# Will this change to a Trainium2 kernel pass its check?

The kernel runs 3 model parts in a row (ditl, santa, persimmon) on the 8 cores of one Trainium2 chip. It is written with Tile and Bass and kept as a source tree under src/, which a build step joins into one file. The check builds it, runs it in the instruction-level simulator with the race detector on, and compares the outputs with a reference. The source before the change passes.

## The change

~~~diff
--- a/src/ditl/ffn.py
+++ b/src/ditl/ffn.py
@@ -1,14 +1,16 @@
-from src.common import bias
+from src.common import bias, norm
 from src.common.section import section
 from src.common.types import ACT
 from src.ditl import out
 from src.santa import fold
+def hidden(m):
+    return [getattr(m, f"hid{i}") for i in range(4)]
 def up(env, m):
     nc, a = env.nc, env.arena
     with section(env, "a_up") as s:
         freed = []
         for j in range(8):
-            ps, w = a.bank(4 + j % 4), env.stream.get(f"a_up{j}")
+            ps, w, hid = a.bank(4 + j % 4), env.stream.get(f"a_up{j}"), hidden(m)[j // 2]
             if j >= 4:
                 nc.tensor.wait_ge(s.act.sem, freed[j - 4])
             for i in range(4):
@@ -18,25 +20,31 @@
             s.free(s.pe, w)
             for i in range(4):
                 n = 4 * j + i
-                s.act.up(nc.scalar.activation(m.hid[:, n, :], ps[:, i * 128 : (i + 1) * 128], ACT.Gelu_apprx_tanh, bias=m.bmod[:, 48 + n : 49 + n]))
+                s.act.up(nc.scalar.activation(hid[:, n % 8, :], ps[:, i * 128 : (i + 1) * 128], ACT.Gelu_apprx_tanh, bias=m.bmod[:, 48 + n : 49 + n]))
             freed.append(s.act.n)
-        s.free(s.pe, m.h2, *a.banks(4, 5, 6, 7))
-        s.free(s.act, m.hid, m.bmod, *a.banks(4, 5, 6, 7))
+            if j >= 4:
+                s.free(s.act, *a.banks(4 + j % 4))
+            if j % 2:
+                s.free(s.act, hid)
+        s.free(s.pe, m.h2)
+        s.free(s.act, m.bmod)
 def down(env, m):
-    nc, a, c = env.nc, env.arena, env.consts
+    nc, a, c, work = env.nc, env.arena, env.consts, env.santa.work
     fold.weights(env, env.santa)
     with section(env, "a_down", 1) as s:
-        for nb in range(2):
-            bias.start(nc, a.bank(nb), c.ones, m.brow, 1, slice(nb * 512, (nb + 1) * 512))
-        for k in range(32):
-            w = env.stream.get(f"a_down{k // 4}")
-            for nb in range(2):
-                last = nc.tensor.matmul(a.bank(nb), m.hid[:, k, :], w[:, k % 4, nb * 512 : (nb + 1) * 512], start=False, stop=k == 31)
-            if k % 4 == 3:
+        for i, cols in enumerate(out.PARTS):
+            bank = a.bank(i)[:, 0 : cols.stop - cols.start]
+            bias.start(nc, bank, c.ones, m.brow, 1, cols)
+            for k in range(32):
+                w = env.stream.get(f"a_down{k // 4}")
+                last = nc.tensor.matmul(bank, hidden(m)[k // 8][:, k % 8, :], w[:, k % 4, cols], start=False, stop=k == 31)
+                if cols is out.PARTS[-1] and k % 4 == 3:
+                    s.pe.up(last)
+                    s.free(s.pe, w)
+            if cols is not out.PARTS[-1]:
                 s.pe.up(last)
-                s.free(s.pe, w)
-        for nb in range(2):
-            out.residual(env, m, s, m.y, m.x1, nb, a.bank(nb), m.gate1)
-        s.free(s.pe, m.hid, m.brow, c.ones, *a.banks(0, 1))
-        s.free(s.dve, m.tmp, m.x1, m.gate1, m.y, *a.banks(0, 1))
+            out.residual(env, m, s, m.y, m.x1, cols, bank, m.gate1)
+            norm.stats(nc, s, m.y[:, cols], work, i)
+        s.free(s.pe, *hidden(m), m.brow, c.ones)
+        s.free(s.dve, m.tmp, m.x1, m.gate1, m.y, work, *a.banks(0, 2))
 
--- a/src/ditl/layer.py
+++ b/src/ditl/layer.py
@@ -19,6 +19,7 @@
     for name in ("b_mod", "b_up"):
         pack.load(nc.sync, name, env.ins["ditl_" + name])
     bias.load(nc.sync, m.brow, [env.ins[name][:] for name in ("ditl_b_o", "ditl_b_down")])
+    mod.load_gates(env, m)
     return pack
 def attention_half(env):
     nc, tc = env.nc, env.tc
@@ -38,16 +39,15 @@
         qkv.fold(env, m, 1)
         pack.turn(nc, env.arena.bank(7), c.ident)
         pack.out(nc, m.bmod[:], "b_mod", "b_up")
+        consts.build_sums(env)
         warm.up(env, 6, 5)
         qkv.first(env, m)
         attention.early(env, m)
-        consts.build_sums(env)
         qkv.second(env, m)
         env.stream.hold()
         weights.mod(env, 1)
         weights.out(env)
         weights.up(env, range(0, 8))
-        mod.load_gates(env, m)
         attention.run(env, m)
         exchange.gather(cc, 3, m.z1[:], m.part1[:], "R i f -> S R (i f)")
         for g, mix in enumerate((m.mix0, m.mix1)):
--- a/src/ditl/ln.py
+++ b/src/ditl/ln.py
@@ -22,7 +22,7 @@
         s.free(s.pool, m.work, c.minus_half)
 def second(env, m, s, idle):
     nc, c = env.nc, env.consts
-    ready = norm.normalise(nc, s, m.xn[:], norm.chunks(m.x1), m.work, 2, cfg.EPS, c.minus_half, idle=idle)
+    ready = norm.normalise(nc, s, m.xn[:], norm.chunks(m.x1), m.work, 3, cfg.EPS, c.minus_half, idle=idle)
     banks = norm.places(env, 2, 8)
     a, b = norm.turn(nc, s, banks, [m.xn[:, k * 128 : (k + 1) * 128] for k in range(8)], c.ident[:], ready)
     nc.vector.wait_ge(s.pe.sem, a)
--- a/src/ditl/out.py
+++ b/src/ditl/out.py
@@ -2,8 +2,9 @@
 from src.common.section import section
 from src.common.types import ADD, MUL
 from src.ditl import ln
-def residual(env, m, s, out, x, nb, bank, gate):
-    nc, cols = env.nc, slice(nb * 512, nb * 512 + 512)
+PARTS = (slice(0, 512), slice(512, 768), slice(768, 1024))
+def residual(env, m, s, out, x, cols, bank, gate):
+    nc = env.nc
     nc.vector.wait_ge(s.pe.sem, s.pe.n)
     n = s.dve.up(nc.vector.tensor_tensor(out=m.tmp[:, cols], in0=bank, in1=gate[:, cols], op=MUL))
     nc.vector.wait_ge(s.dve.sem, n)
@@ -14,18 +15,18 @@
     nc, a, c = env.nc, env.arena, env.consts
     ws = [env.stream.get(f"a_o{j}") for j in range(2)]
     with section(env, "a_out", 1) as s:
-        for nb in range(2):
-            cols = slice(nb * 512, (nb + 1) * 512)
-            bias.start(nc, a.bank(nb), c.ones, m.brow, 0, cols)
+        for i, cols in enumerate(PARTS):
+            bank = a.bank((0, 1, 6)[i])[:, 0 : cols.stop - cols.start]
+            bias.start(nc, bank, c.ones, m.brow, 0, cols)
             for r in range(8):
-                last = nc.tensor.matmul(a.bank(nb), m.mixes[:, r].rearrange("p g i -> p (g i)"), ws[r // 4][:, r % 4, cols], start=False, stop=r == 7)
+                last = nc.tensor.matmul(bank, m.mixes[:, r].rearrange("p g i -> p (g i)"), ws[r // 4][:, r % 4, cols], start=False, stop=r == 7)
             s.pe.up(last)
-            if nb == 0:
+            if i == 0:
                 env.stream.go(nc.tensor)
-            residual(env, m, s, m.x1, m.x, nb, a.bank(nb), m.gate0)
-            norm.stats(nc, s, m.x1[:, cols], m.work, nb)
-        s.free(s.pe, *ws, m.mixes, m.brow, c.ones, *a.banks(0))
-        s.free(s.dve, m.tmp, m.x, m.x1, m.gate0, m.work, *a.banks(0))
+            residual(env, m, s, m.x1, m.x, cols, bank, m.gate0)
+            norm.stats(nc, s, m.x1[:, cols], m.work, i)
+        s.free(s.pe, *ws, m.mixes, m.brow, c.ones)
+        s.free(s.dve, m.tmp, m.x, m.x1, m.gate0, m.work, *a.banks(0, 6))
 def norm_second(env, m):
     c, a = env.consts, env.arena
     with section(env, "a_ln2", 1) as s:
--- a/src/ditl/plan.py
+++ b/src/ditl/plan.py
@@ -19,7 +19,7 @@
     "pt": ([128, 2, 8, 512], BF16, A + 12 * KB),
     "xs0": ([128, 8, 8, 64], BF16, A + 12 * KB),
     "xs1": ([128, 8, 8, 64], BF16, A + 20 * KB),
-    "hid": ([128, 32, 128], BF16, A + 28 * KB),
+    **{f"hid{i}": ([128, 8, 128], BF16, A + (28 + 2 * i) * KB) for i in range(4)},
     "wf": ([128, 3, 8, 128], BF16, A + 28 * KB),
     "xt": ([128, 2, 8, 64], BF16, A + 34 * KB),
     "sh": ([128, 8], BF16, A + 36 * KB),
--- a/src/santa/attention.py
+++ b/src/santa/attention.py
@@ -1,5 +1,6 @@
 from src.common.section import section
 from src.common.types import ACT, AX, BF16, MAX
+from src.santa import qkv
 ITEMS = [(t, h) for t in (5, 4, 3, 2, 1, 0) for h in (0, 1)]
 N = len(ITEMS)
 class Attention:
@@ -7,11 +8,12 @@
         self.env, self.m, self.s, self.nc, self.c = env, m, s, env.nc, env.consts
         zero = [0] * (N + 5)
         self.maxed, self.weighed, self.turned, self.out, self.mixed, self.normed, self.back, self.last = (list(zero) for _ in range(8))
+        self.rest = qkv.Rest(env, m, s)
     def scores(self, i):
         nc, m, s, c, (t, h) = self.nc, self.m, self.s, self.c, ITEMS[i]
         pair, n = self.env.arena.bank(2 * (i % 2), 2), (t + 1) * 128
         q = m.q[:, h, t * 128 : (t + 1) * 128]
-        nc.tensor.wait_ge(s.act.sem, self.weighed[i - 2])
+        nc.tensor.wait_ge(s.act.sem, max(self.weighed[i - 2], self.rest.queries[h] if t < 3 else 0))
         for lo in range(0, n, 512):
             hi, bank = min(lo + 512, n), pair[:, lo // 512, :]
             last = nc.tensor.matmul(bank[:, : hi - lo], q, m.kt[:, lo:hi], start=True, stop=hi < n)
@@ -37,7 +39,9 @@
     def mix(self, i):
         nc, m, s, t = self.nc, self.m, self.s, ITEMS[i][0]
         bank = self.env.arena.bank(6 + i % 2)[:, 0:128]
-        nc.tensor.wait_ge(s.dve.sem, max(self.out[i], self.last[i - 2]))
+        nc.tensor.wait_ge(s.dve.sem, max(self.out[i], self.last[i - 2], self.rest.values if i == 0 else 0))
+        if i == 1:
+            nc.tensor.wait_ge(s.act.sem, self.rest.queries[0])
         for j in range(t + 1):
             last = nc.tensor.matmul(bank, m.pt[:, i % 2, j * 128 : (j + 1) * 128], m.v[:, j, :], start=j == 0, stop=j == t)
         self.mixed[i] = s.pe.up(last)
@@ -62,8 +66,11 @@
             for step, at in ((a.scores, i), (a.turn, i - 2), (a.mix, i - 3), (a.finish, i - 4)):
                 if 0 <= at < N:
                     step(at)
-        everything = env.arena.banks(*range(8))
-        s.free(s.pe, m.q, m.kt, m.v, m.p, m.pt, m.mixq, c.ident, c.causal_t, *everything)
-        s.free(s.dve, m.nm, m.sums, m.rec, m.pt, *everything)
-        s.free(s.act, m.p, m.nm, m.sums, m.rec, m.mixq, *everything)
+            a.rest.step(i)
+        banks = env.arena.banks
+        s.free(s.pe, m.q, m.kt, m.v, m.p, m.pt, m.mixq, c.ident, c.causal_t)
+        s.free(s.dve, m.v, m.sums, m.rec, m.pt, *banks(6, 7))
+        s.free(s.dve, *banks(4, 5), at=a.out[N - 1])
+        s.free(s.act, m.q, *banks(0, 2), at=a.weighed[N - 1])
+        s.free(s.act, m.p, m.nm, m.sums, m.rec, m.mixq)
 
--- a/src/santa/ffn.py
+++ b/src/santa/ffn.py
@@ -3,7 +3,7 @@
 from src.common.types import ACT, ADD
 from src.santa import config as cfg
 def up(env, m, g, part, bias, hold_pool=False):
-    nc, a, h2s, hid = env.nc, env.arena, (m.h2s0, m.h2s1)[g], (m.hid0, m.hid1)[g]
+    nc, a, h2s, hid = env.nc, env.arena, (m.h2s0, m.h2s1)[g], getattr(m, f"hid{g}{part}")
     ws = [env.stream.get(f"b_up{j}") for j in range(4)]
     with section(env, f"b_up{g}{part}", part % 2) as s:
         groups = Groups(env, s, (4, 5))
@@ -12,13 +12,12 @@
                 for k in range(cfg.KT):
                     last = nc.tensor.matmul(bank[:, 0:384], ws[k // 4][:, k % 4, n * 128 : (n + 1) * 128], h2s[:, :, k, :], start=k == 0, stop=k == cfg.KT - 1)
                 return last
-            out = hid[:, n, :].rearrange("p (t s i) -> p s t i", t=3, s=8)
+            out = hid[:, n % 2, :].rearrange("p (t s i) -> p s t i", t=3, s=8)
             gelu = lambda bank: [nc.scalar.activation(out, bank[:, 0:384].rearrange("p (s t i) -> p s t i", s=8, t=3), ACT.Gelu_apprx_tanh, bias=m.cols[:, bias + n : bias + n + 1])]
             groups.run(matmuls, (nc.scalar, s.act, gelu))
             if hold_pool and n == 0:
                 nc.gpsimd.wait_ge(s.pe.sem, s.pe.n)
                 env.stream.go(nc.tensor)
-            s.free(s.pe, a.psum[4 + n % 2])
             s.free(s.act, a.psum[4 + n % 2])
         if g == 0 and part == 3:
             nc.scalar.preload_act_table(ACT.Exp)
@@ -26,7 +25,7 @@
         s.free(s.pe, h2s, *ws)
         s.free(s.act, hid, m.cols)
 def down(env, m, g, nb):
-    nc, a, hid = env.nc, env.arena, (m.hid0, m.hid1)[g]
+    nc, a, hids = env.nc, env.arena, [getattr(m, f"hid{g}{i}") for i in range(4)]
     part = (m.part0, m.part1, m.part2, m.part0)[nb] if g else (m.part0, m.part1)[nb % 2]
     ws = [env.stream.get(f"b_down{j}") for j in range(4)]
     with section(env, f"b_down{g}{nb}", nb % 2) as s:
@@ -34,13 +33,12 @@
         for t in range(3):
             def matmuls(bank):
                 for k in range(cfg.HID):
-                    last = nc.tensor.matmul(bank, hid[:, k, t * 128 : (t + 1) * 128], ws[k // 2][:, k % 2, nb * 512 : (nb + 1) * 512], start=k == 0, stop=k == cfg.HID - 1)
+                    last = nc.tensor.matmul(bank, hids[k // 2][:, k % 2, t * 128 : (t + 1) * 128], ws[k // 2][:, k % 2, nb * 512 : (nb + 1) * 512], start=k == 0, stop=k == cfg.HID - 1)
                 return last
             groups.run(matmuls, (nc.scalar, s.act, lambda bank: [nc.scalar.copy(part[:, t, :], bank)]))
-            s.free(s.pe, a.psum[groups.banks[t % 2]])
             s.free(s.act, a.psum[groups.banks[t % 2]])
         env.stream.go(nc.tensor)
-        s.free(s.pe, hid, *ws)
+        s.free(s.pe, *hids, *ws)
         s.free(s.act, part)
     return part
 def add_up(env, m, g, nb, which, stats=None):
@@ -58,7 +56,7 @@
             nc.vector.wait_ge(s.dve.sem, n)
             s.dve.up(nc.vector.bn_stats(out=stats[rows, 6 * nb : 6 * nb + 6], in_=y[rows]))
             s.free(s.dve, stats)
-        s.free(s.pe, z, fold, *a.banks(4 + nb % 2))
+        s.free(s.pe, z, fold)
         s.free(s.dve, y, m.x1, *a.banks(4 + nb % 2))
     return y[rows]
 
--- a/src/santa/layer.py
+++ b/src/santa/layer.py
@@ -15,15 +15,13 @@
     weights.out(env, range(4))
 def attention_half(env):
     tc, m, x = env.tc, env.santa, env.ditl.y
-    with tc.collective(replica_groups=ALL, shared_outs=[m.xs0[:], m.xs1[:], m.kvs[:], m.mixes[:]], sems=4) as cc:
-        warm.up(env, 6, 7)
+    with tc.collective(replica_groups=ALL, shared_outs=[m.xs0[:], m.xs1[:], m.mixes[:]], sems=3) as cc:
+        warm.up(env, 2, 7)
         ln.first(env, m, x)
+        for slot, (g, xs) in enumerate(((1, m.xs1), (0, m.xs0))):
+            exchange.gather(cc, slot, xs[:], m.xt[:, g], "R p k i -> S p R k i")
         env.pack_b.out(env.nc, m.cols[:], "b_q", "b_m")
         fold.bias_out(env, m)
-        exchange.gather(cc, 0, m.xs1[:], m.xt[:, 1], "R p k i -> S p R k i")
-        qkv.keys_values(env, m)
-        exchange.gather(cc, 2, m.kvs[:], m.kv[:], "R p k t -> S p R k t")
-        exchange.gather(cc, 1, m.xs0[:], m.xt[:, 0], "R p k i -> S p R k i")
         env.stream.hold()
         weights.out(env, range(4, 8))
         weights.up(env, (0, 1))
@@ -32,12 +30,12 @@
         env.stream.hold()
         weights.up(env, (2, 3))
         persimmon_weights.keys(env)
-        warm.up(env, 24, 3)
-        qkv.queries(env, m)
-        qkv.order(env, m)
+        warm.up(env, 14, 3)
+        qkv.later(env, m)
+        qkv.keys(env, m)
         attention.run(env, m)
         for g, mix in ((1, m.mix1), (0, m.mix0)):
-            exchange.scatter(cc, 3, m.mixes[:, :, :, 64 * g : 64 * g + 48], mix[:], "R p h (S i) -> S p R h i", wait=g == 0, acquire=m.mixes[:])
+            exchange.scatter(cc, 2, m.mixes[:, :, :, 64 * g : 64 * g + 48], mix[:], "R p h (S i) -> S p R h i", wait=g == 0, acquire=m.mixes[:])
     warm.up(env, 16, 3)
     at = {name: env.pack_b.at[name][0] for name in env.pack_b.at}
     with tc.collective(replica_groups=ALL, shared_outs=[env.y0_all[:, :, :], m.h2s1[:]], sems=2) as cc:
--- a/src/santa/ln.py
+++ b/src/santa/ln.py
@@ -1,4 +1,4 @@
-from src.common import norm
+from src.common import norm, warm
 from src.common.section import section
 from src.common.types import ACT, ADD, BF16, MUL
 from src.santa import config as cfg
@@ -7,9 +7,7 @@
 def first(env, m, x):
     nc, c, a = env.nc, env.consts, env.arena
     with section(env, "b_ln1") as s:
-        for i in range(2):
-            norm.stats(nc, s, x[:, i * 512 : (i + 1) * 512], m.work, i)
-        ready = norm.normalise(nc, s, m.xn[:], norm.chunks(x), m.work, 2, cfg.EPS, c.minus_half)[-1]
+        ready = norm.normalise(nc, s, m.xn[:], norm.chunks(x), m.work, 3, cfg.EPS, c.minus_half, idle=warm.pace(env, 3))[-1]
         banks = norm.places(env, 0, 8)
         one, two = norm.turn(nc, s, banks, [m.xn[:, k:1024:8] for k in range(8)], c.ident[:], [ready] * 2)
         for i, (eng, up, n, lo, hi, copy) in enumerate(((nc.vector, s.dve, one, 0, 5, nc.vector.tensor_copy), (nc.scalar, s.act, two, 5, 8, nc.scalar.copy))):
@@ -19,11 +17,11 @@
         nc.scalar.preload_act_table(ACT.Exp)
         s.free(s.dve, x, m.xn, m.work, m.xt, c.minus_half, *a.banks(0))
         s.free(s.act, m.xt, *a.banks(0))
-        s.free(s.pe, c.ident, m.xn, *a.banks(0))
+        s.free(s.pe, c.ident, m.xn, c.ones, c.blocks, *a.banks(2))
         s.free(s.pool, m.work, c.minus_half)
-def second(env, m, s, cols):
+def second(env, m, s, cols, idle):
     nc, c, a = env.nc, env.consts, env.arena
-    ready = norm.normalise(nc, s, m.xn2[:], norm.chunks(m.x1), m.work, 4, cfg.EPS, c.minus_half)
+    ready = norm.normalise(nc, s, m.xn2[:], norm.chunks(m.x1), m.work, 5, cfg.EPS, c.minus_half, idle=idle)
     banks = norm.places(env, 0, 16)
     for b, n in enumerate(norm.turn(nc, s, banks, [m.xn2[:, k * 128 : (k + 1) * 128] for k in range(16)], c.ident[:], ready)):
         eng = (nc.vector, nc.scalar)[b % 2]
--- a/src/santa/out.py
+++ b/src/santa/out.py
@@ -1,4 +1,4 @@
-from src.common import bias, norm
+from src.common import bias, norm, warm
 from src.common.section import section
 from src.common.types import ADD
 from src.santa import ln
@@ -7,12 +7,15 @@
     bias.load(env.nc.sync, m.brow, halves)
 def part(nb):
     return slice(nb * 512, (nb + 1) * 512), slice(nb % 2 * 512, (nb % 2 + 1) * 512)
+PARTS = [(nb, slice(0, 512)) for nb in range(3)] + [(3, slice(0, 256)), (3, slice(256, 512))]
+def within(whole, cols):
+    return slice(whole.start + cols.start, whole.start + cols.stop)
 def run(env, m, x, cols):
     nc, a, c, added = env.nc, env.arena, env.consts, []
     ws = [env.stream.get(f"b_o{j}") for j in range(8)]
     with section(env, "b_out", 1) as s:
-        for nb in range(4):
-            bank, (wide, half) = a.bank(4 + nb), part(nb)
+        for i, (nb, piece) in enumerate(PARTS):
+            bank, (wide, half) = a.bank(4 + nb)[:, piece], (within(whole, piece) for whole in part(nb))
             bias.start(nc, bank, c.ones, m.brow, nb // 2, half)
             for k in range(16):
                 last = nc.tensor.matmul(bank, m.mixes[:, k // 2, k % 2, :], ws[k // 2][:, k % 2, wide], start=False, stop=k == 15)
@@ -21,17 +24,17 @@
             nc.vector.wait_ge(s.pe.sem, s.pe.up(last))
             added.append(s.dve.up(nc.vector.tensor_tensor(out=m.x1[:, wide], in0=bank, in1=x[:, half], op=ADD)))
             nc.vector.wait_ge(s.dve.sem, added[-1])
-            norm.stats(nc, s, m.x1[:, wide], m.work, nb)
+            norm.stats(nc, s, m.x1[:, wide], m.work, i)
         s.free(s.pe, *ws, m.mixes)
         s.free(s.dve, x)
         for nb in range(4):
-            nc.tensor.wait_ge(s.dve.sem, added[nb])
+            nc.tensor.wait_ge(s.dve.sem, added[nb + nb // 3])
             last = bias.start(nc, a.bank(4 + nb), c.ones, m.brow, 2 + nb // 2, part(nb)[1], stop=True)
         s.pe.up(last)
-        s.free(s.pe, m.brow, c.ones, *a.banks(4, 5, 6, 7))
-        ln.second(env, m, s, cols)
-        s.free(s.pe, m.xn2, c.ident, *a.banks(0, 2))
-        s.free(s.dve, m.x1, m.xn2, m.work, m.cols, m.h2, *a.banks(0, 2, 4, 5, 6, 7))
+        s.free(s.pe, m.brow, *a.banks(4, 5, 6, 7))
+        ln.second(env, m, s, cols, warm.pace(env, 3))
+        s.free(s.pe, m.xn2, c.ident, c.ones, c.blocks, *a.banks(2))
+        s.free(s.dve, m.x1, m.xn2, m.work, m.cols, m.h2, *a.banks(0, 2))
         s.free(s.act, m.h2, m.cols, *a.banks(0, 2))
         s.free(s.pool, m.work, c.minus_half)
 def add_bias(env, m):
--- a/src/santa/plan.py
+++ b/src/santa/plan.py
@@ -15,8 +15,6 @@
     "xt": ([128, 2, 8, 48], BF16, A + 40 * KB),
     "xs0": ([128, 8, 8, 48], BF16, A + 12 * KB),
     "xs1": ([128, 8, 8, 48], BF16, A + 18 * KB),
-    "kv": ([128, 2, 96], BF16, A + 42 * KB),
-    "kvs": ([128, 8, 2, 96], BF16, A + 24 * KB),
     "q": ([128, 2, 768], BF16, A + 28 * KB),
     "kt": ([128, 768], BF16, A + 31 * KB),
     "vt": ([128, 768], BF16, A + 32 * KB + 512),
@@ -35,8 +33,7 @@
     "h2": ([128, 2, 16, 48], BF16, A + 24 * KB),
     "h2s1": ([128, 8, 16, 48], BF16, A + 40 * KB),
     "h2s0": ([128, 8, 16, 48], BF16, A + 52 * KB),
-    "hid0": ([128, 8, 384], BF16, A + 28 * KB),
-    "hid1": ([128, 8, 384], BF16, A + 34 * KB),
+    **{f"hid{g}{i}": ([128, 2, 384], BF16, A + (28 + 6 * g) * KB + 1536 * i) for g in range(2) for i in range(4)},
     "part0": ([128, 3, 512], BF16, A + 20 * KB),
     "part1": ([128, 3, 512], BF16, A + 23 * KB),
     "part2": ([128, 3, 512], BF16, A),
--- a/src/santa/qkv.py
+++ b/src/santa/qkv.py
@@ -1,55 +1,56 @@
-from src.common.groups import Groups
 from src.common.section import section
-from src.common.types import ACT, BF16
+from src.common.types import ACT, ADD, BF16, MUL
 from src.santa import config as cfg
-def keys_values(env, m):
+Q0, Q1, K, V = range(4)
+def project(env, m, s, g, i, b, eng, go=False):
+    nc, xs, bank, cols = env.nc, (m.xs0, m.xs1)[g], env.arena.bank(b)[:, 0:384], slice(384 * g, 384 * g + 384)
+    for k in range(8):
+        last = nc.tensor.matmul(bank, m.wf[:, k, 128 * i : 128 * i + 128], xs[:, :, k, :], start=k == 0, stop=k == 7)
+        if go and k == 0:
+            env.stream.go(nc.tensor)
+    out, scale, bias = (m.q[:, 0, cols], m.q[:, 1, cols], m.kt[:, cols], m.vt[:, cols])[i], cfg.SCALE if i < K else 1.0, m.bias[:, i : i + 1]
+    eng.wait_ge(s.pe.sem, s.pe.up(last))
+    if eng is nc.vector:
+        return s.dve.up(nc.vector.tensor_scalar(out=out, in0=bank, scalar1=scale, scalar2=bias, op0=MUL, op1=ADD))
+    return s.act.up(nc.scalar.activation(out, bank, ACT.Identity, bias=bias, scale=scale))
+def turn_values(env, m, s, g, count, n, bank):
+    nc = env.nc
+    nc.tensor.wait_ge(count.sem, n)
+    for t in range(3):
+        last = nc.tensor.transpose(bank[:, 128 * t : 128 * t + 128], m.vt[:, 384 * g + 128 * t : 384 * g + 128 * t + 128], env.consts.ident[:])
+    nc.vector.wait_ge(s.pe.sem, s.pe.up(last))
+    return s.dve.up(nc.vector.tensor_copy(m.v[:, 3 * g : 3 * g + 3, :], bank.rearrange("p (t f) -> p t f", t=3)))
+def later(env, m):
+    nc, a, c = env.nc, env.arena, env.consts
+    with section(env, "b_qkv1") as s:
+        project(env, m, s, 1, K, 4, nc.scalar)
+        s.free(s.act, *a.banks(4))
+        n = project(env, m, s, 1, V, 5, nc.vector)
+        s.free(s.dve, *a.banks(5))
+        project(env, m, s, 1, Q0, 6, nc.scalar)
+        turn_values(env, m, s, 1, s.dve, n, a.bank(0).bitcast(BF16)[:, 0:384])
+        project(env, m, s, 1, Q1, 7, nc.vector)
+        s.free(s.pe, m.xs1, m.wf, m.vt, c.ident)
+        s.free(s.act, m.kt, m.q, m.bias, *a.banks(6))
+        s.free(s.dve, m.vt, m.v, m.q, m.bias, *a.banks(0, 7))
+def keys(env, m):
     nc, a = env.nc, env.arena
-    with section(env, "b_kv", 1) as s:
-        for i in range(2):
-            ps = a.bank(4 + i)[:, 0:96]
-            for k in range(8):
-                last = nc.tensor.matmul(ps, m.wf[:, k, 256 + 128 * i : 384 + 128 * i], m.xt[:, :, k, :], start=k == 0, stop=k == 7)
-            n, bias = s.pe.up(last), m.bias[:, 2 + i : 3 + i]
-            (nc.vector, nc.scalar)[i].wait_ge(s.pe.sem, n)
-            if i == 0:
-                s.dve.up(nc.vector.tensor_scalar_add(m.kv[:, i, :], ps, bias))
-            else:
-                s.act.up(nc.scalar.activation(m.kv[:, i, :], ps, ACT.Identity, bias=bias))
-        s.free(s.pe, m.wf, m.xt, *a.banks(4, 5))
-        s.free(s.dve, m.kv, m.bias, *a.banks(4))
-        s.free(s.act, m.kv, m.bias, *a.banks(5))
-def queries(env, m):
-    nc, a = env.nc, env.arena
-    with section(env, "b_q") as s:
-        groups = Groups(env, s, (4, 5, 6, 7))
-        for g, xs in ((1, m.xs1), (0, m.xs0)):
-            for h in range(2):
-                def matmuls(bank):
-                    for k in range(8):
-                        last = nc.tensor.matmul(bank[:, 0:384], m.wf[:, k, h * 128 : (h + 1) * 128], xs[:, :, k, :], start=k == 0, stop=k == 7)
-                        if g + h + k == 0:
-                            env.stream.go(nc.tensor)
-                    return last
-                out, bias = m.q[:, h, g * 384 : (g + 1) * 384], m.bias[:, h : h + 1]
-                groups.run(matmuls, (nc.scalar, s.act, lambda bank: [nc.scalar.activation(out, bank[:, 0:384], ACT.Identity, bias=bias, scale=cfg.SCALE)]))
-            s.free(s.pe, xs)
-        s.free(s.pe, m.wf, *a.banks(4, 5, 6, 7))
-        s.free(s.act, m.q, m.bias, *a.banks(4, 5, 6, 7))
-def order(env, m):
-    nc, a, c = env.nc, env.arena, env.consts
-    ps = a.bank(0).bitcast(BF16)
-    with section(env, "b_order", 1) as s:
-        for g in range(2):
-            for i, (dst, copy, up) in enumerate(((m.kt, nc.scalar.copy, s.act), (m.vt, nc.vector.tensor_copy, s.dve))):
-                src = m.kvs[:, :, i, g * 48 : (g + 1) * 48]
-                up.up(copy(dst[:, g * 384 : (g + 1) * 384].rearrange("p (r i) -> p r i", r=8), src))
-        s.free(s.act, m.kt, m.kvs)
-        s.free(s.dve, m.kvs)
-        nc.tensor.wait_ge(s.dve.sem, s.dve.n)
-        for t in range(6):
-            last = nc.tensor.transpose(ps[:, t * 128 : (t + 1) * 128], m.vt[:, t * 128 : (t + 1) * 128], c.ident[:])
-        nc.vector.wait_ge(s.pe.sem, s.pe.up(last))
-        s.dve.up(nc.vector.tensor_copy(m.v[:], ps[:, 0:768].rearrange("p (t f) -> p t f", t=6)))
-        s.free(s.pe, m.vt, c.ident, *a.banks(0))
-        s.free(s.dve, m.vt, m.v, *a.banks(0))
+    with section(env, "b_k0", 1) as s:
+        project(env, m, s, 0, K, 5, nc.scalar, go=True)
+        s.free(s.pe, m.xs0, m.wf)
+        s.free(s.act, m.kt, m.bias, *a.banks(5))
+class Rest:
+    def __init__(self, env, m, s):
+        self.env, self.m, self.s, self.bank, self.queries = env, m, s, env.arena.bank, [0, 0]
+    def step(self, i):
+        env, m, s, act = self.env, self.m, self.s, self.env.nc.scalar
+        if i == 1:
+            self.vt = project(env, m, s, 0, V, 6, act)
+        if i == 2:
+            self.values = turn_values(env, m, s, 0, s.act, self.vt, self.bank(6).bitcast(BF16)[:, 640:1024])
+            self.queries[0] = project(env, m, s, 0, Q0, 7, act)
+        if i == 4:
+            self.queries[1] = project(env, m, s, 0, Q1, 1, act)
+            s.free(s.pe, m.xs0, m.wf, m.vt)
+            s.free(s.act, m.vt, m.bias)
 
~~~

## Review

The diff splits hid tiles, replaces the key/value exchange by local projection, and moves frees. This read of section.py is to show how a section's free marks the release point of a tile, what the at argument that b_attention now passes means, and how s.pe, s.act and s.dve are counted.

~~~text
$ cat -n src/common/section.py | sed -n '1,26p'
1	from contextlib import contextmanager
2	ENGINES = ("pe", "act", "dve", "pool", "sp")
3	class Count:
4	    def __init__(self, sem):
5	        self.sem, self.n = sem, 0
6	    def up(self, inst, by=1):
7	        inst.then_inc(self.sem, by)
8	        self.n += by
9	        return self.n
10	class Section:
11	    def __init__(self, sems, done):
12	        self.done = done
13	        for name, sem in zip(ENGINES, sems):
14	            setattr(self, name, Count(sem))
15	    def free(self, count, *tensors, at=None):
16	        self.done.setdefault((count.sem, count.n if at is None else at), []).extend(t[:] for t in tensors)
17	@contextmanager
18	def section(env, name, which=0):
19	    done = {}
20	    s = Section(env.sems[which], done)
21	    with env.tc.tile_critical(name=name, done=done):
22	        yield s
23	        for e in ENGINES:
24	            c = getattr(s, e)
25	            if c.n:
26	                done.setdefault((c.sem, c.n), [])
~~~

section.py line 16 keys each freed tile to a semaphore value. This read of warm.py is to show what pace and up do: which engine they run on, which bank they write, which tiles they read, and which semaphores they wait on.

~~~text
$ cat -n src/common/warm.py | sed -n '1,17p'
1	from src.common.section import section
2	def one(env, bank):
3	    c = env.consts
4	    return env.nc.tensor.matmul(env.arena.bank(bank), c.ones[:], c.blocks[:].rearrange("p b f -> p (b f)"), start=True, stop=True)
5	def pace(env, bank):
6	    def f(count, n):
7	        env.nc.tensor.wait_ge(count.sem, count.n)
8	        for _ in range(n):
9	            one(env, bank)
10	    return f
11	def up(env, n, bank, which=0):
12	    c = env.consts
13	    with section(env, "warm", which) as s:
14	        for _ in range(n):
15	            last = one(env, bank)
16	        s.pe.up(last)
17	        s.free(s.pe, c.ones, c.blocks, *env.arena.banks(bank))
~~~

The diff shows only parts of the SANTA attention. This read is to show the whole step order: which bank and which semaphore each of scores, turn, mix and finish uses, and what each one waits for.

~~~text
$ cat -n src/santa/attention.py | sed -n '1,68p'
1	from src.common.section import section
2	from src.common.types import ACT, AX, BF16, MAX
3	ITEMS = [(t, h) for t in (5, 4, 3, 2, 1, 0) for h in (0, 1)]
4	N = len(ITEMS)
5	class Attention:
6	    def __init__(self, env, m, s):
7	        self.env, self.m, self.s, self.nc, self.c = env, m, s, env.nc, env.consts
8	        zero = [0] * (N + 5)
9	        self.maxed, self.weighed, self.turned, self.out, self.mixed, self.normed, self.back, self.last = (list(zero) for _ in range(8))
10	    def scores(self, i):
11	        nc, m, s, c, (t, h) = self.nc, self.m, self.s, self.c, ITEMS[i]
12	        pair, n = self.env.arena.bank(2 * (i % 2), 2), (t + 1) * 128
13	        q = m.q[:, h, t * 128 : (t + 1) * 128]
14	        nc.tensor.wait_ge(s.act.sem, self.weighed[i - 2])
15	        for lo in range(0, n, 512):
16	            hi, bank = min(lo + 512, n), pair[:, lo // 512, :]
17	            last = nc.tensor.matmul(bank[:, : hi - lo], q, m.kt[:, lo:hi], start=True, stop=hi < n)
18	        last = nc.tensor.matmul(bank[:, n - 128 - lo : n - lo], c.ident[:], c.causal_t[:], start=False, stop=True)
19	        nc.vector.wait_ge(s.pe.sem, s.pe.up(last))
20	        flat = pair.rearrange("p b f -> p (b f)")[:, :n]
21	        self.maxed[i] = s.dve.up(nc.vector.tensor_reduce(out=m.nm[:, i : i + 1], in_=flat, axis=AX, op=MAX, negate=True))
22	        nc.scalar.wait_ge(s.dve.sem, self.maxed[i])
23	        nc.scalar.wait_ge(s.pe.sem, self.turned[i - 3])
24	        self.weighed[i] = s.act.up(nc.scalar.activation(m.p[:, i % 3, :n], flat, ACT.Exp, bias=m.nm[:, i : i + 1], accum_out=m.sums[:, i : i + 1]))
25	    def turn(self, i):
26	        nc, m, s, c, n = self.nc, self.m, self.s, self.c, (ITEMS[i][0] + 1) * 128
27	        bank = self.env.arena.bank(4 + i % 2).bitcast(BF16)
28	        nc.tensor.wait_ge(s.act.sem, self.weighed[i])
29	        nc.tensor.wait_ge(s.dve.sem, self.out[i - 2])
30	        for j in range(0, n, 128):
31	            last = nc.tensor.transpose(bank[:, j : j + 128], m.p[:, i % 3, j : j + 128], c.ident[:])
32	        self.turned[i] = s.pe.up(last)
33	        nc.vector.wait_ge(s.act.sem, self.weighed[i])
34	        s.dve.up(nc.vector.reciprocal(m.rec[:, i : i + 1], m.sums[:, i : i + 1]))
35	        nc.vector.wait_ge(s.pe.sem, self.turned[i])
36	        self.out[i] = s.dve.up(nc.vector.tensor_copy(m.pt[:, i % 2, :n], bank[:, :n]))
37	    def mix(self, i):
38	        nc, m, s, t = self.nc, self.m, self.s, ITEMS[i][0]
39	        bank = self.env.arena.bank(6 + i % 2)[:, 0:128]
40	        nc.tensor.wait_ge(s.dve.sem, max(self.out[i], self.last[i - 2]))
41	        for j in range(t + 1):
42	            last = nc.tensor.matmul(bank, m.pt[:, i % 2, j * 128 : (j + 1) * 128], m.v[:, j, :], start=j == 0, stop=j == t)
43	        self.mixed[i] = s.pe.up(last)
44	        nc.scalar.wait_ge(s.pe.sem, self.mixed[i])
45	        nc.scalar.wait_ge(s.dve.sem, self.out[i])
46	        self.normed[i] = s.act.up(nc.scalar.activation(m.mixq[:, i % 2, :], bank, ACT.Copy, scale=m.rec[:, i : i + 1]))
47	    def finish(self, i):
48	        nc, m, s, c, (t, h) = self.nc, self.m, self.s, self.c, ITEMS[i]
49	        bank = self.env.arena.bank(6 + i % 2).bitcast(BF16)[:, 512:640]
50	        nc.tensor.wait_ge(s.act.sem, self.normed[i])
51	        self.back[i] = s.pe.up(nc.tensor.transpose(bank, m.mixq[:, i % 2, :], c.ident[:]))
52	        nc.vector.wait_ge(s.pe.sem, self.back[i])
53	        mix = (m.mix0, m.mix1)[t // 3]
54	        self.last[i] = s.dve.up(nc.vector.tensor_copy(mix[:, h, (t % 3) * 128 : (t % 3 + 1) * 128], bank))
55	        if i in (5, 11):
56	            s.free(s.dve, mix)
57	def run(env, m):
58	    c = env.consts
59	    with section(env, "b_attention") as s:
60	        a = Attention(env, m, s)
61	        for i in range(N + 4):
62	            for step, at in ((a.scores, i), (a.turn, i - 2), (a.mix, i - 3), (a.finish, i - 4)):
63	                if 0 <= at < N:
64	                    step(at)
65	        everything = env.arena.banks(*range(8))
66	        s.free(s.pe, m.q, m.kt, m.v, m.p, m.pt, m.mixq, c.ident, c.causal_t, *everything)
67	        s.free(s.dve, m.nm, m.sums, m.rec, m.pt, *everything)
68	        s.free(s.act, m.p, m.nm, m.sums, m.rec, m.mixq, *everything)
~~~

The diff removes kv and kvs from the SANTA plan and splits hid0 and hid1. This read is to show the full SANTA placement with every offset.

~~~text
$ cat -n src/santa/plan.py | sed -n '1,45p'
1	from src.common.types import BF16, F32, KB
2	A = 4 * KB
3	T = A + 196 * KB
4	TABLE = {
5	    "wf": ([128, 8, 512], BF16, A + 44 * KB),
6	    "ga": ([128, 2, 2, 8], BF16, A + 58 * KB + 512),
7	    "ga32": ([128, 2, 2, 8], F32, A + 58 * KB + 576),
8	    "fold": ([128, 2, 256], F32, A + 59 * KB),
9	    "rows": ([44, 128], BF16, A + 96 * KB),
10	    "cols": ([128, 44], F32, T + 6688),
11	    "bias": ([128, 4], F32, T + 6880),
12	    "work": ([128, 64], F32, A + 8 * KB),
13	    "brow": ([128, 1024], BF16, A),
14	    "xn": ([128, 1024], BF16, A + 6 * KB),
15	    "xt": ([128, 2, 8, 48], BF16, A + 40 * KB),
16	    "xs0": ([128, 8, 8, 48], BF16, A + 12 * KB),
17	    "xs1": ([128, 8, 8, 48], BF16, A + 18 * KB),
18	    "kv": ([128, 2, 96], BF16, A + 42 * KB),
19	    "kvs": ([128, 8, 2, 96], BF16, A + 24 * KB),
20	    "q": ([128, 2, 768], BF16, A + 28 * KB),
21	    "kt": ([128, 768], BF16, A + 31 * KB),
22	    "vt": ([128, 768], BF16, A + 32 * KB + 512),
23	    "v": ([128, 6, 128], BF16, A + 34 * KB),
24	    "mixes": ([128, 8, 2, 128], BF16, A + 36 * KB),
25	    "p": ([128, 3, 768], BF16, A + 44 * KB),
26	    "pt": ([128, 2, 768], BF16, A + 49 * KB),
27	    "mixq": ([128, 2, 128], BF16, A + 52 * KB),
28	    "nm": ([128, 12], F32, A + 52 * KB + 512),
29	    "sums": ([128, 12], F32, A + 52 * KB + 576),
30	    "rec": ([128, 12], F32, A + 52 * KB + 640),
31	    "mix0": ([128, 2, 384], BF16, A + 64 * KB),
32	    "mix1": ([128, 2, 384], BF16, A + 65 * KB + 512),
33	    "x1": ([128, 2048], F32, A + 12 * KB),
34	    "xn2": ([128, 2048], BF16, A + 20 * KB),
35	    "h2": ([128, 2, 16, 48], BF16, A + 24 * KB),
36	    "h2s1": ([128, 8, 16, 48], BF16, A + 40 * KB),
37	    "h2s0": ([128, 8, 16, 48], BF16, A + 52 * KB),
38	    "hid0": ([128, 8, 384], BF16, A + 28 * KB),
39	    "hid1": ([128, 8, 384], BF16, A + 34 * KB),
40	    "part0": ([128, 3, 512], BF16, A + 20 * KB),
41	    "part1": ([128, 3, 512], BF16, A + 23 * KB),
42	    "part2": ([128, 3, 512], BF16, A),
43	    **{f"z{i}": ([128, 3, 512], BF16, A + (64 + 3 * i) * KB) for i in range(4)},
44	    **{f"y{i}": ([128, 512], BF16, A + (4 + i) * KB) for i in range(4)},
45	}
~~~

The SANTA half of the change moves gathers, projections and warm work. This read is to show the SANTA layer order from the start: the prefetch calls, the sections and the streams around the attention half.

~~~text
$ cat -n src/santa/layer.py | sed -n '1,75p'
1	from src.common import exchange, warm
2	from src.common.types import ALL
3	from src.ditl import layer as ditl
4	from src.persimmon import layer as persimmon
5	from src.persimmon import weights as persimmon_weights
6	from src.santa import attention, ffn, fold, ln, out, plan, qkv, weights
7	def load(env):
8	    env.santa = env.arena.table("b", plan.TABLE)
9	    env.pack_b = fold.load(env, env.santa)
10	    env.nc.vector.memset(env.santa.mixes[:], 0.0)
11	def early(env):
12	    nc, m = env.nc, env.santa
13	    env.pack_b.turn(nc, env.arena.bank(3), env.consts.ident)
14	    fold.bias(env, m)
15	    weights.out(env, range(4))
16	def attention_half(env):
17	    tc, m, x = env.tc, env.santa, env.ditl.y
18	    with tc.collective(replica_groups=ALL, shared_outs=[m.xs0[:], m.xs1[:], m.kvs[:], m.mixes[:]], sems=4) as cc:
19	        warm.up(env, 6, 7)
20	        ln.first(env, m, x)
21	        env.pack_b.out(env.nc, m.cols[:], "b_q", "b_m")
22	        fold.bias_out(env, m)
23	        exchange.gather(cc, 0, m.xs1[:], m.xt[:, 1], "R p k i -> S p R k i")
24	        qkv.keys_values(env, m)
25	        exchange.gather(cc, 2, m.kvs[:], m.kv[:], "R p k t -> S p R k t")
26	        exchange.gather(cc, 1, m.xs0[:], m.xt[:, 0], "R p k i -> S p R k i")
27	        env.stream.hold()
28	        weights.out(env, range(4, 8))
29	        weights.up(env, (0, 1))
30	        out.load(env, m)
31	        persimmon.load(env)
32	        env.stream.hold()
33	        weights.up(env, (2, 3))
34	        persimmon_weights.keys(env)
35	        warm.up(env, 24, 3)
36	        qkv.queries(env, m)
37	        qkv.order(env, m)
38	        attention.run(env, m)
39	        for g, mix in ((1, m.mix1), (0, m.mix0)):
40	            exchange.scatter(cc, 3, m.mixes[:, :, :, 64 * g : 64 * g + 48], mix[:], "R p h (S i) -> S p R h i", wait=g == 0, acquire=m.mixes[:])
41	    warm.up(env, 16, 3)
42	    at = {name: env.pack_b.at[name][0] for name in env.pack_b.at}
43	    with tc.collective(replica_groups=ALL, shared_outs=[env.y0_all[:, :, :], m.h2s1[:]], sems=2) as cc:
44	        ditl.finish(env, cc, 1)
45	        out.run(env, m, x, (at["g_m"], at["b_m"]))
46	        exchange.gather(cc, 0, m.h2s1[:], m.h2[:, 1], "R p k i -> S p R k i")
47	    env.b_up = at["b_up"]
48	    persimmon.coefficients(env)
49	    persimmon.turn_keys(env)
50	    out.add_bias(env, m)
51	    warm.up(env, 4, 3)
52	def down(env, cc, slot, g, nb):
53	    m = env.santa
54	    part = ffn.down(env, m, g, nb)
55	    exchange.scatter(cc, slot, getattr(m, f"z{nb}")[:], part[:], "R (S i) t f -> S (R i) t f", i=16)
56	def add_up(env, cc, slot, g, nb, which):
57	    m, dst = env.santa, env.y1[g][nb]
58	    y = ffn.add_up(env, m, g, nb, which, env.persimmon.work if g else None)
59	    exchange.to_core_0(env, cc, slot, [dst[r] for r in range(8)], y, dst)
60	def store(env, g, nb):
61	    cols = slice(nb * 512, (nb + 1) * 512)
62	    with exchange.on_core_0(env):
63	        env.nc.sync.dma_start(out=env.outs[1][384 * g : 384 * g + 384, cols].rearrange("(r i) f -> r i f", i=48), in_=env.y1[g][nb])
64	def block_1(env):
65	    tc, m, stream = env.tc, env.santa, env.stream
66	    stream.hold()
67	    weights.down(env)
68	    landing = [m.h2s0[:], m.z0[:], m.z1[:], m.z2[:], m.z3[:], env.y1[1][0:2]]
69	    with tc.collective(replica_groups=ALL, shared_outs=landing, sems=7) as cc:
70	        for part in range(4):
71	            ffn.up(env, m, 1, part, env.b_up, hold_pool=part == 0)
72	            stream.pause()
73	            if part == 0:
74	                exchange.gather(cc, 6, m.h2s0[:], m.h2[:, 0], "R p k i -> S p R k i")
75	        ditl.store(env, (0,))
~~~

plan.py lines 5, 25 and 26 put wf at A+44 KB with 8 times 512 times 2 bytes, over p at A+44 KB and pt at A+49 KB, and the changed attention section reads wf after writing p. Where do the docs state how a critical section orders overlapping tiles?

~~~text
$ grep -rnE 'tile_critical|overlap' docs
(library or docs, not printed)
~~~

Which library files hold checks on overlapping memory?

~~~text
$ grep -rnE 'tile_critical|overlap|def .*critical' lib/concourse
(library or docs, not printed)
~~~

The docs grep pointed to 02-tile.md lines 118 to 157 on critical sections. This read is to show how aliases on shared bytes are treated inside a body and at its edges, and how done counts act.

~~~text
$ cat -n docs/trainium-docs/programming-models/02-tile.md | sed -n '116,185p'
(library or docs, not printed)
~~~

By 02-tile.md line 118 Tile puts no wait between two instructions of one body, and by line 154 its ordering of aliases, with done=, holds outside a body and at the edges, so wf against p within b_attention is the kernel's own duty. The bodies of the old qkv functions are printed in the diff. This read of fold.py is to show when weights fills wf, from which tiles, on which engine, and what bias_out reads.

~~~text
$ cat -n src/santa/fold.py | sed -n '1,39p'
1	from src.common import columns
2	from src.common.section import section
3	from src.common.types import ADD, MUL
4	from src.santa import config as cfg
5	def load(env, m):
6	    nc = env.nc
7	    for i, name in enumerate(("santa_g_a", "santa_b_a")):
8	        nc.sync.dma_start(out=m.ga[:, i], in_=env.ins[name][:].rearrange("(h p k) -> p h k", p=128, k=8))
9	    pack = columns.Pack(m.rows)
10	    for name in ("b_q", "b_k", "b_v", "b_up", "g_m", "b_m"):
11	        pack.load(nc.sync, name, env.ins["santa_" + name])
12	    return pack
13	def weights(env, m):
14	    nc, wkv, wq = env.nc, env.stream.get("b_kv"), env.stream.get("b_q")
15	    with section(env, "b_fold", 1) as s:
16	        s.dve.up(nc.vector.tensor_copy(m.ga32[:], m.ga[:]))
17	        nc.vector.wait_ge(s.dve.sem, s.dve.n)
18	        for k in range(8):
19	            for i, (w1, w2, view) in enumerate((
20	                (wq[:, 0, k, :], wq[:, 1, k, :], lambda t: t),
21	                (wkv[:, :, 0, k, :], wkv[:, :, 1, k, :], lambda t: t.rearrange("p (i c) -> p i c", i=2)),
22	            )):
23	                n = s.dve.up(nc.vector.tensor_scalar_mul(view(m.fold[:, i, :]), w2, m.ga32[:, 0, 1, k : k + 1]))
24	                nc.vector.wait_ge(s.dve.sem, n)
25	                s.dve.up(nc.vector.scalar_tensor_tensor(out=view(m.wf[:, k, 256 * i : 256 * i + 256]), in0=w1, scalar=m.ga32[:, 0, 0, k : k + 1], in1=view(m.fold[:, i, :]), op0=MUL, op1=ADD))
26	        s.free(s.dve, m.ga, m.ga32, m.fold, m.wf, wkv, wq)
27	def bias(env, m):
28	    nc, wkv, wq, ps = env.nc, env.stream.get("b_kv"), env.stream.get("b_q"), env.arena.bank(6)
29	    with section(env, "b_bias", 0) as s:
30	        for i in range(4):
31	            for h in range(2):
32	                for k in range(8):
33	                    w = wq[:, h, k, 128 * i : 128 * i + 128] if i < 2 else wkv[:, i - 2, h, k, :]
34	                    last = nc.tensor.matmul(ps[:, i : i + 1], w, m.ga[:, 1, h, k : k + 1], start=h + k == 0, stop=h * k == 7)
35	        s.pe.up(last)
36	        s.free(s.pe, wkv, wq, m.ga, *env.arena.banks(6))
37	def bias_out(env, m):
38	    env.nc.vector.tensor_tensor(out=m.bias[:], in0=env.arena.bank(6)[:, 0:4], in1=m.cols[:, 0:4], op=ADD)
39	    env.nc.vector.tensor_scalar_mul(m.bias[:, 0:2], m.bias[:, 0:2], cfg.SCALE)
~~~

fold.py line 25 writes wf. A new hazard is warm.pace on bank 3 ahead of pack_b.out. Does columns.py leave the turned columns in bank 3 until out?

~~~text
$ cat -n src/common/columns.py | sed -n '1,15p'
1	from src.common.types import BF16, P
2	class Pack:
3	    def __init__(self, rows):
4	        self.rows, self.at, self.used, self.bank = rows, {}, 0, None
5	    def load(self, eng, name, vector):
6	        n = vector.shape[0] // P
7	        self.at[name] = (self.used, n)
8	        eng.dma_start(out=self.rows[self.used : self.used + n, :], in_=vector[:].rearrange("(n p) -> n p", p=P))
9	        self.used += n
10	    def turn(self, nc, bank, ident):
11	        self.bank = bank.bitcast(BF16)[:, : self.used]
12	        nc.tensor.transpose(self.bank, self.rows[: self.used, :], ident[: self.used, : self.used])
13	    def out(self, nc, dst, first, last):
14	        lo, hi = self.at[first][0], sum(self.at[last])
15	        nc.vector.tensor_copy(dst, self.bank[:, lo:hi])
~~~

columns.py line 11 keeps a view of the bank and line 15 copies from it, so bank 3 must hold until pack_b.out. The library grep pointed to race_detector.pyi lines 46 and 245. Line 46 says that byte overlap does not matter for some pair of accesses, and the changed SANTA out.run puts two pieces into bank 7. This read is to show which pairs the detector reports.

~~~text
$ cat -n lib/concourse/race_detector.pyi | sed -n '1,80p'
(library or docs, not printed)
~~~

race_detector.pyi lines 44 to 49 name as a conflict the unordered use of one PSUM bank by two engines in the same 32-partition quadrant, and writes to one bank by matmuls of different row tiles. The changed out.run writes two 256-column pieces of bank 7. This read of the old santa/out.py is to show the lines that the diff leaves out: what PE waits for between one bank and the next, and whether DVE reads a bank while PE writes it.

~~~text
$ cat -n src/santa/out.py | sed -n '1,44p'
1	from src.common import bias, norm
2	from src.common.section import section
3	from src.common.types import ADD
4	from src.santa import ln
5	def load(env, m):
6	    halves = [env.ins[name][h : h + 1024] for name in ("santa_b_o", "santa_b_down") for h in (0, 1024)]
7	    bias.load(env.nc.sync, m.brow, halves)
8	def part(nb):
9	    return slice(nb * 512, (nb + 1) * 512), slice(nb % 2 * 512, (nb % 2 + 1) * 512)
10	def run(env, m, x, cols):
11	    nc, a, c, added = env.nc, env.arena, env.consts, []
12	    ws = [env.stream.get(f"b_o{j}") for j in range(8)]
13	    with section(env, "b_out", 1) as s:
14	        for nb in range(4):
15	            bank, (wide, half) = a.bank(4 + nb), part(nb)
16	            bias.start(nc, bank, c.ones, m.brow, nb // 2, half)
17	            for k in range(16):
18	                last = nc.tensor.matmul(bank, m.mixes[:, k // 2, k % 2, :], ws[k // 2][:, k % 2, wide], start=False, stop=k == 15)
19	                if nb + k == 0:
20	                    env.stream.go(nc.tensor)
21	            nc.vector.wait_ge(s.pe.sem, s.pe.up(last))
22	            added.append(s.dve.up(nc.vector.tensor_tensor(out=m.x1[:, wide], in0=bank, in1=x[:, half], op=ADD)))
23	            nc.vector.wait_ge(s.dve.sem, added[-1])
24	            norm.stats(nc, s, m.x1[:, wide], m.work, nb)
25	        s.free(s.pe, *ws, m.mixes)
26	        s.free(s.dve, x)
27	        for nb in range(4):
28	            nc.tensor.wait_ge(s.dve.sem, added[nb])
29	            last = bias.start(nc, a.bank(4 + nb), c.ones, m.brow, 2 + nb // 2, part(nb)[1], stop=True)
30	        s.pe.up(last)
31	        s.free(s.pe, m.brow, c.ones, *a.banks(4, 5, 6, 7))
32	        ln.second(env, m, s, cols)
33	        s.free(s.pe, m.xn2, c.ident, *a.banks(0, 2))
34	        s.free(s.dve, m.x1, m.xn2, m.work, m.cols, m.h2, *a.banks(0, 2, 4, 5, 6, 7))
35	        s.free(s.act, m.h2, m.cols, *a.banks(0, 2))
36	        s.free(s.pool, m.work, c.minus_half)
37	def add_bias(env, m):
38	    nc, a = env.nc, env.arena
39	    with section(env, "b_bd", 0) as s:
40	        for nb in range(4):
41	            wide = part(nb)[0]
42	            s.dve.up(nc.vector.tensor_tensor(out=m.x1[:, wide], in0=a.bank(4 + nb), in1=m.x1[:, wide], op=ADD))
43	            s.free(s.dve, *a.banks(4 + nb))
44	        s.free(s.dve, m.x1)
~~~

In b_out there is no PE wait between the two pieces that share bank 7. Does the check report the unordered accesses to wf and p, or a later fault?

## Verdict

1. The change computes the group-0 V and Q projections inside b_attention (Rest.step at i = 1, 2, 4), so wf is still read there. Before, b_q and b_kv finished with wf and Tile ordered p behind it at the section edge.
2. SANTA plan.py lines 5, 25 and 26: wf is A+44 to A+52 KB, p is A+44 to A+48.5 KB, pt is A+49 to A+52 KB. The diff moves none of them. Tile puts no wait between two instructions of one body (02-tile.md line 118).
3. At i = 0, ACT writes p[:, 0] (attention.py line 24) after its waits for maxed[0] (line 22) and for turned[-3], whose entry is still 0 (line 23). At i = 1, PE reads wf[:, 0, 384:512], bytes 768 to 1024 of it, and waits for no weighed value. Nothing orders these two accesses: a data race. At i = 2 Q0 reads bytes that p now holds; a bad read is the weaker alternative.
4. In b_out, two pieces share bank 7. PE writes the second while DVE reads the first, with no PE wait between: a bank conflict (race_detector.pyi lines 44 to 49).
5. ln.first now paces in bank 3, where pack_b waits until pack_b.out (columns.py lines 11 and 15). The columns are likely wrong, but that is ordered.
6. Closed: mix waits for rest.values and queries[0]; bank 1 is free at i = 4.

Forecast: data race.

## The check

~~~text
tile_stack_ditl_santa_persimmon.py: 50 modules, 1850 lines
E   concourse.bass_interp.WorkerRaceCondition: Worker process crashed during simulation: 1 (exit code 1), 2 (exit code 1), 3 (exit code 1), 4 (exit code 1), 5 (exit code 1), 6 (exit code 1), 7 (exit code 1), 8 (exit code 1)
E   Worker 1 raised bass_rust.RaceCondition: Single-core race (core 0)
E   WRITE(timed_kernel/b_p_1334) without proper synchronization with prior op READ(timed_kernel/b_wf_1316) which is PE instruction #1077, but this WRITE is only synchronized with PE instructions through #1073.
E   Prior Instruction I-2256 :  PE Matmult out=[dt.float32@bank6_set:[[512, 128], [1, 384]]] in=[dt.bfloat16@timed_kernel/b_xs0_1327_set:[[3072, 128], [384, 8], [1, 48]], dt.bfloat16@timed_kernel/b_wf_1316_set+384:[[4096, 128], [1, 128]]] start_tensor_calc=True stop_tensor_calc=False tile_size=(128, 128) tile_position=(0, 0)  layer=timed_kernel
E   Current Instruction I-2246 : ACT Activation wait:S[DMAHOSTGEN0_88]>=48 out=[dt.bfloat16@timed_kernel/b_p_1334_set:[[2304, 128], [1, 768]], dt.float32@timed_kernel/b_sums_1338_set:[[12, 128], [1, 1]]] in=[dt.float32@pair0_set:[[1024, 128], [1, 768]], dt.float32@timed_kernel/b_nm_1337_set:[[12, 128], [1, 1]], 1, 0] func=ActivationFunctionType.Exp  update:S[act0]++1 layer=timed_kernel
E   Prior READ AP: PhysicalAccessPattern(ap=[[4096, 128], [1, 128]], offset=384, dtype=dt.bfloat16, dynamic_ap_info=None, memref='timed_kernel/b_wf_1316', memsetref='timed_kernel/b_wf_1316_set', shape_register=None, bass_ap=None)
E   Current WRITE AP: PhysicalAccessPattern(ap=[[2304, 128], [1, 768]], offset=0, dtype=dt.bfloat16, dynamic_ap_info=None, memref='timed_kernel/b_p_1334', memsetref='timed_kernel/b_p_1334_set', shape_register=None, bass_ap=None)
E   Shadow view of prior READ:400
E   Shadow view of current WRITE:1577
E   Prior Instruction Traceback:
E     File "test_sim_stack_ditl_santa_persimmon.py", line 1161, in test_tile_stack_ditl_santa_persimmon
E       _rtest()
E     File "test_sim_stack_ditl_santa_persimmon.py", line 867, in test_tile_stack_ditl_santa_persimmon
E       _ret = tile_stack_ditl_santa_persimmon_kernel(tc, ins, outs)
E     File "src/main.py:24, in tile_stack_ditl_santa_persimmon_kernel
E       schedule__run(env)
E     File "src/schedule.py:8, in schedule__run
E       santa_layer__attention_half(env)
E     File "src/santa/layer.py:36, in santa_layer__attention_half
E       santa_attention__run(env, m)
E     File "src/santa/attention.py:69, in santa_attention__run
E       a.rest.step(i)
E     File "src/santa/qkv.py:48, in step
E       self.vt = santa_qkv__project(env, m, s, 0, santa_qkv__V, 6, act)
E     File "src/santa/qkv.py:8, in santa_qkv__project
E       last = nc.tensor.matmul(bank, m.wf[:, k, 128 * i : 128 * i + 128], xs[:, :, k, :], start=k == 0, stop=k == 7)
E   Current Instruction Traceback:
E     File "test_sim_stack_ditl_santa_persimmon.py", line 1161, in test_tile_stack_ditl_santa_persimmon
E       _rtest()
E     File "test_sim_stack_ditl_santa_persimmon.py", line 867, in test_tile_stack_ditl_santa_persimmon
E       _ret = tile_stack_ditl_santa_persimmon_kernel(tc, ins, outs)
E     File "src/main.py:24, in tile_stack_ditl_santa_persimmon_kernel
E       schedule__run(env)
E     File "src/schedule.py:8, in schedule__run
E       santa_layer__attention_half(env)
E     File "src/santa/layer.py:36, in santa_layer__attention_half
E       santa_attention__run(env, m)
E     File "src/santa/attention.py:68, in santa_attention__run
E       step(at)
E     File "src/santa/attention.py:26, in scores
E       self.weighed[i] = s.act.up(nc.scalar.activation(m.p[:, i % 3, :n], flat, common_types__ACT.Exp, bias=m.nm[:, i : i + 1], accum_out=m.sums[:, i : i + 1]))
E   caused by RuntimeError: in instruction I-2246: OpDebugInfo(OpDebugInfoData { op_name: None, tensorizer_id: None, filename: Some("tile_stack_ditl_santa_persimmon.py"), lineno: Some(1445), bass_funcname: Some("santa_attention__Attention.scores"), kernel_name: Some("test_tile_stack_ditl_santa_persimmon:timed_kernel"), 
E   (The other workers' errors are in this exception's `raised`, and on stderr.)
1 failed
~~~

## Finding the cause

The run named the race: ACT writes b_p while PE reads b_wf in step, as forecast. plan.py needs p and pt off A+44 to A+52 KB; kvs left A+24 to A+27 KB, and A+53 to A+57.5 KB shows no SANTA tile of the attention. Which PERSIMMON tiles lie on those bytes?

~~~text
$ grep -rnE 'KB|A =|T =' src/persimmon/plan.py
1:from src.common.types import BF16, F32, KB
2:A = 4 * KB
3:T = A + 196 * KB
5:    "xn": ([128, 2048], BF16, A + 34 * KB),
6:    "h": ([128, 16, 48], BF16, A + 38 * KB),
7:    "hs": ([128, 16, 48], BF16, A + 40 * KB),
10:    "qd": ([48, 4, 2, 64], BF16, A + 3 * KB),
11:    "v": ([48, 4, 64], BF16, A + 39 * KB + 512),
12:    "rot": ([48, 2, 4, 64], F32, A + 26 * KB),
13:    "t2": ([48, 2, 4, 64], F32, A + 10 * KB),
14:    "sel": ([128, 192, 8], F32, A + 40 * KB),
15:    "px": ([128, 24, 9, 8], BF16, A + 46 * KB),
16:    "rec": ([128, 192], F32, A + 50 * KB),
17:    "u": ([128, 192], BF16, A + 51 * KB),
18:    "vp": ([64, 192], F32, A + 34 * KB),
19:    "mixes": ([128, 8, 2, 48], BF16, A + 36 * KB + 512),
29:    "e9": ([128, 24, 9], F32, A + 34 * KB + 768),
30:    "small": ([128, 4, 32], F32, A + 35 * KB + 608),
31:    "mix": ([128, 2, 48], BF16, A + 9 * KB + 256),
32:    "gb": ([128, 2, 16], BF16, A + 9 * KB + 448),
33:    "gains": ([48, 2, 64], BF16, A + 9 * KB + 512),
34:    "angle": ([48, 2, 16], BF16, A + 9 * KB + 768),
36:    "sf": ([48, 2, 32], F32, A + 8 * KB + 512),
37:    "work": ([128, 32], F32, A + 8 * KB + 768),
38:    "ss": ([48, 24], F32, A + 9 * KB),
~~~

Which lines of the changed SANTA plan hold an offset, so that the places proposed for p and pt can be compared with each tile that is live during the attention?

~~~text
$ grep -rnE KB src/santa/plan.py
1:from src.common.types import BF16, F32, KB
2:A = 4 * KB
3:T = A + 196 * KB
5:    "wf": ([128, 8, 512], BF16, A + 44 * KB),
6:    "ga": ([128, 2, 2, 8], BF16, A + 58 * KB + 512),
7:    "ga32": ([128, 2, 2, 8], F32, A + 58 * KB + 576),
8:    "fold": ([128, 2, 256], F32, A + 59 * KB),
9:    "rows": ([44, 128], BF16, A + 96 * KB),
12:    "work": ([128, 64], F32, A + 8 * KB),
14:    "xn": ([128, 1024], BF16, A + 6 * KB),
15:    "xt": ([128, 2, 8, 48], BF16, A + 40 * KB),
16:    "xs0": ([128, 8, 8, 48], BF16, A + 12 * KB),
17:    "xs1": ([128, 8, 8, 48], BF16, A + 18 * KB),
18:    "q": ([128, 2, 768], BF16, A + 28 * KB),
19:    "kt": ([128, 768], BF16, A + 31 * KB),
20:    "vt": ([128, 768], BF16, A + 32 * KB + 512),
21:    "v": ([128, 6, 128], BF16, A + 34 * KB),
22:    "mixes": ([128, 8, 2, 128], BF16, A + 36 * KB),
23:    "p": ([128, 3, 768], BF16, A + 44 * KB),
24:    "pt": ([128, 2, 768], BF16, A + 49 * KB),
25:    "mixq": ([128, 2, 128], BF16, A + 52 * KB),
26:    "nm": ([128, 12], F32, A + 52 * KB + 512),
27:    "sums": ([128, 12], F32, A + 52 * KB + 576),
28:    "rec": ([128, 12], F32, A + 52 * KB + 640),
29:    "mix0": ([128, 2, 384], BF16, A + 64 * KB),
30:    "mix1": ([128, 2, 384], BF16, A + 65 * KB + 512),
31:    "x1": ([128, 2048], F32, A + 12 * KB),
32:    "xn2": ([128, 2048], BF16, A + 20 * KB),
33:    "h2": ([128, 2, 16, 48], BF16, A + 24 * KB),
34:    "h2s1": ([128, 8, 16, 48], BF16, A + 40 * KB),
35:    "h2s0": ([128, 8, 16, 48], BF16, A + 52 * KB),
36:    **{f"hid{g}{i}": ([128, 2, 384], BF16, A + (28 + 6 * g) * KB + 1536 * i) for g in range(2) for i in range(4)},
37:    "part0": ([128, 3, 512], BF16, A + 20 * KB),
38:    "part1": ([128, 3, 512], BF16, A + 23 * KB),
40:    **{f"z{i}": ([128, 3, 512], BF16, A + (64 + 3 * i) * KB) for i in range(4)},
41:    **{f"y{i}": ([128, 512], BF16, A + (4 + i) * KB) for i in range(4)},
~~~

PERSIMMON loads start inside the SANTA attention half, so their readers and writers matter as well. This read is to show what persimmon.load touches at that time.

~~~text
$ cat -n src/persimmon/layer.py | sed -n '1,46p'
1	from src.common import consts, exchange
2	from src.persimmon import keys, ln, out, plan, prepare, proj, scores, softmax, values, weights
3	from src.persimmon import rotate as turns
4	def load(env):
5	    m = env.persimmon = env.arena.table("c", plan.TABLE)
6	    prepare.load(env, m)
7	def coefficients(env):
8	    prepare.coefficients(env, env.persimmon)
9	    consts.ready_pool(env, ln.ROWS)
10	def turn_keys(env):
11	    keys.turn(env, env.persimmon)
12	def load_projection(env, i):
13	    weights.projection(env, i)
14	def load_values(env, js):
15	    weights.values(env, js)
16	def load_output(env):
17	    weights.out(env)
18	def norm(env):
19	    m = env.santa
20	    ln.run(env, env.persimmon, (m.y0, m.y1, m.y2, m.y3))
21	def share(env, cc, slot, slot2):
22	    m, ys = env.persimmon, [getattr(env.santa, f"y{i}") for i in range(4)]
23	    exchange.from_core_7(env, cc, slot, m.hs[:], lambda r: m.h[:])
24	    exchange.from_core_7(env, cc, slot2, m.xr[:], lambda r: ys[r // 2][64:112, (r % 2) * 256 : (r % 2 + 1) * 256])
25	def project(env):
26	    m = env.persimmon
27	    proj.run(env, m)
28	    out.base(env, m)
29	def rotate(env):
30	    turns.run(env, env.persimmon)
31	def score(env):
32	    m = env.persimmon
33	    turns.place(env, m)
34	    scores.run(env, m)
35	    softmax.run(env, m)
36	def weigh(env):
37	    values.run(env, env.persimmon)
38	def mix(env, cc, slot):
39	    exchange.gather(cc, slot, env.persimmon.mixes[:], env.persimmon.mix[:], "R p k t -> S p R k t")
40	def output(env, cc, slot):
41	    m = env.persimmon
42	    out.run(env, m)
43	    exchange.to_core_0(env, cc, slot, [m.ys[:, r, :] for r in range(8)], m.y[:], m.ys[:])
44	def finish(env):
45	    with exchange.on_core_0(env):
46	        env.nc.sync.dma_start(out=env.outs[2][:, :], in_=env.persimmon.ys[:].rearrange("p r f -> p (r f)"))
~~~

The PERSIMMON plan has rows whose offset did not match the search, lines 8, 9, 20 to 28, 35 and 39. This read is to show those places, since persimmon.load may fill some of them while the SANTA attention runs.

~~~text
$ cat -n src/persimmon/plan.py | sed -n '1,40p'
1	from src.common.types import BF16, F32, KB
2	A = 4 * KB
3	T = A + 196 * KB
4	TABLE = {
5	    "xn": ([128, 2048], BF16, A + 34 * KB),
6	    "h": ([128, 16, 48], BF16, A + 38 * KB),
7	    "hs": ([128, 16, 48], BF16, A + 40 * KB),
8	    "t": ([128, 768], F32, A),
9	    "qkv": ([48, 2, 4, 64], F32, A),
10	    "qd": ([48, 4, 2, 64], BF16, A + 3 * KB),
11	    "v": ([48, 4, 64], BF16, A + 39 * KB + 512),
12	    "rot": ([48, 2, 4, 64], F32, A + 26 * KB),
13	    "t2": ([48, 2, 4, 64], F32, A + 10 * KB),
14	    "sel": ([128, 192, 8], F32, A + 40 * KB),
15	    "px": ([128, 24, 9, 8], BF16, A + 46 * KB),
16	    "rec": ([128, 192], F32, A + 50 * KB),
17	    "u": ([128, 192], BF16, A + 51 * KB),
18	    "vp": ([64, 192], F32, A + 34 * KB),
19	    "mixes": ([128, 8, 2, 48], BF16, A + 36 * KB + 512),
20	    "ys": ([48, 8, 256], BF16, A),
21	    "bias": ([48, 3, 256], BF16, T),
22	    "base": ([48, 256], F32, T + 1536),
23	    "xr": ([48, 256], BF16, T + 2560),
24	    "bo": ([48, 256], BF16, T + 3072),
25	    "y": ([48, 256], BF16, T + 2560),
26	    "qm": ([128, 24, 2, 8], BF16, T + 4096),
27	    "s9": ([128, 24, 9], F32, T + 4864),
28	    "p9": ([128, 24, 9], BF16, T + 5728),
29	    "e9": ([128, 24, 9], F32, A + 34 * KB + 768),
30	    "small": ([128, 4, 32], F32, A + 35 * KB + 608),
31	    "mix": ([128, 2, 48], BF16, A + 9 * KB + 256),
32	    "gb": ([128, 2, 16], BF16, A + 9 * KB + 448),
33	    "gains": ([48, 2, 64], BF16, A + 9 * KB + 512),
34	    "angle": ([48, 2, 16], BF16, A + 9 * KB + 768),
35	    "cf": ([48, 2, 64], F32, T + 3584),
36	    "sf": ([48, 2, 32], F32, A + 8 * KB + 512),
37	    "work": ([128, 32], F32, A + 8 * KB + 768),
38	    "ss": ([48, 24], F32, A + 9 * KB),
39	    "newc": ([48, 2, 4, 16], F32, T + 6176),
40	}
~~~

Which lines of prepare.py and its neighbours start a DMA or name a tile to be filled during the load, and could any lie at A+24 to A+27 KB or A+53 to A+57.5 KB?

~~~text
$ grep -rnE 'dma_start|stream\.load|slot=' src/persimmon
src/persimmon/layer.py:46:        env.nc.sync.dma_start(out=env.outs[2][:, :], in_=env.persimmon.ys[:].rearrange("p r f -> p (r f)"))
src/persimmon/weights.py:4:        env.stream.load(f"c_k{j}", [128, 8, 512], lambda t, j=j: [(t[:], w[:, 8 * j : 8 * j + 8, :])], slot=12 + j)
src/persimmon/weights.py:8:        env.stream.load(f"c_v{j}", [128, 8, 512], lambda t, j=j: [(t[:], w[:, 8 * j : 8 * j + 8, :])], slot=8 + j)
src/persimmon/weights.py:11:    env.stream.load(f"c_w{n}", [128, 16, 256], lambda t: [(t[:], env.ins[f"persimmon_w_{n}"].rearrange("(p k) c -> p k c", k=16))], slot=9 + i)
src/persimmon/weights.py:13:    env.stream.load("c_o", [128, 16, 256], lambda t: [(t[:], env.ins["persimmon_w_o"].rearrange("(k p) c -> p k c", p=128))], slot=11)
src/persimmon/prepare.py:7:        nc.sync.dma_start(out=m.bias[:, i, :], in_=broadcast(ins[f"persimmon_b_{n}"], 256, 48))
src/persimmon/prepare.py:8:    nc.sync.dma_start(out=m.bo[:], in_=broadcast(ins["persimmon_b_o"], 256, 48))
src/persimmon/prepare.py:10:        nc.sync.dma_start(out=m.gb[:, i, :], in_=ins[n][:].rearrange("(p k) -> p k", k=16))
src/persimmon/prepare.py:12:        nc.sync.dma_start(out=m.gains[:, i, :], in_=broadcast(ins[n], 64, 48))
src/persimmon/prepare.py:14:        nc.sync.dma_start(out=m.angle[:, i, :], in_=ins[n][:, :].broadcast_to([48, cfg.ROPE]))
~~~

The PERSIMMON tiles that persimmon.load fills lie at T or A+9 KB plus 448 and up, off both candidate places; src/persimmon/weights.py line 4 gives c_k0 slot 12. Where do y0_all and y1 lie, and does any of them share A+24 to A+27 KB or A+53 to A+57.5 KB?

~~~text
$ grep -rnE 'y0_all|y1 =|\.place\(|alloc_sbuf' src
src/ditl/layer.py:74:    exchange.to_core_0(env, cc, slot, [env.y0_all[r] for r in range(8)], m.y[:], env.y0_all[:, :, :])
src/ditl/layer.py:80:            env.nc.sync.dma_start(out=rows.rearrange("i r f -> r i f"), in_=env.y0_all[:, p : p + n, :])
src/common/arena.py:17:        return self.nc.alloc_sbuf_tensor_at(name, list(shape), dtype, offset=self.base + at)
src/common/arena.py:21:            setattr(out, name, self.place(f"{layer}_{name}", shape, dtype, at))
src/common/stream.py:25:        t = self.env.arena.place(f"w_{name}", shape, BF16, at)
src/common/env.py:8:        self.y0_all = self.nc.dram_tensor("y0_all", [8, 128, 1024], BF16)
src/common/env.py:9:        self.y1 = [self.nc.dram_tensor(f"y1_{g}", [4, 8, 48, 512], BF16) for g in range(2)]
src/santa/layer.py:41:    with tc.collective(replica_groups=ALL, shared_outs=[env.y0_all[:, :, :], m.h2s1[:]], sems=2) as cc:
src/persimmon/layer.py:33:    turns.place(env, m)
~~~

The search showed y0_all and y1 in DRAM (env.py lines 8 and 9), so neither shares SBUF with the candidate places. No tile of the attention and no tile that persimmon.load fills lies there on the printed plans. Does the check pass the attention once p and pt leave the bytes of wf?

The race detector names the Exp at santa/attention.py line 26 writing b_p, against the V matmul of qkv.py line 8 reading b_wf, reached from a.rest.step(i) at attention.py line 69. In plan.py lines 5, 23 and 24, wf covers A+44 to A+52 KB, p A+44 to A+48.5 KB and pt A+49 to A+52 KB. The old code was done with wf before b_attention, and Tile ordered p behind it. The change runs the last V and Q projections inside that section through Rest.step and left p and pt in place, so ACT overwrites wf while PE still needs it. A wait alone would not do: the later projections would read probabilities. The patch puts pt at A+24 KB, vacated by kvs, and p at A+53 KB.

~~~diff
--- a/src/santa/plan.py
+++ b/src/santa/plan.py
@@ -20,8 +20,8 @@
     "vt": ([128, 768], BF16, A + 32 * KB + 512),
     "v": ([128, 6, 128], BF16, A + 34 * KB),
     "mixes": ([128, 8, 2, 128], BF16, A + 36 * KB),
-    "p": ([128, 3, 768], BF16, A + 44 * KB),
-    "pt": ([128, 2, 768], BF16, A + 49 * KB),
+    "p": ([128, 3, 768], BF16, A + 53 * KB),
+    "pt": ([128, 2, 768], BF16, A + 24 * KB),
     "mixq": ([128, 2, 128], BF16, A + 52 * KB),
     "nm": ([128, 12], F32, A + 52 * KB + 512),
     "sums": ([128, 12], F32, A + 52 * KB + 576),
~~~

The race between b_p and b_wf should be gone, since neither p nor pt shares a byte with wf. The run likely goes past b_attention and then stops at the bank conflict in b_out, where PE writes one half of bank 7 while DVE reads the other half.

~~~text
tile_stack_ditl_santa_persimmon.py: 50 modules, 1850 lines
E   concourse.bass_interp.WorkerRaceCondition: Worker process crashed during simulation: 1 (exit code 1), 2 (exit code 1), 3 (exit code 1), 4 (exit code 1), 5 (exit code 1), 6 (exit code 1), 7 (exit code 1), 8 (exit code 1)
E   Worker 1 raised bass_rust.PsumBankConflict: PSUM bank conflict (core 0): DVE READ(bank7) and the earlier PE WRITE(bank7) both use PSUM bank 7, partitions 0-31, and nothing orders them: the earlier instruction is PE instruction #1309 and engine DVE is only synchronized with PE instructions through #1305. Two engines may not access one 2048-byte PSUM bank within the same 32-partition quadrant at the same time, reads included and whether or not their bytes overlap (here partitions 0-127 on PE and 0-127 on DVE): the bank is one single-ported RAM per partition and the hardware does not arbitrate. On trn2 the NEFF runs to completion and NRT reports TRAINIUM_NC_ERROR_TYPE_PSUM_COLLISION (NRT_EXEC_COMPLETED_WITH_ERR, code 1004), a colliding read can return corrupted data and a colliding Activation or DVE write is mostly dropped; measured for every pairing of a PE write, an Activation read or write and a DVE read or write in one block, clean across quadrants and across banks. Order the two with a semaphore wait, or put them on different banks. (neuron-cc's scheduler fences such pairs, in 
E   Prior Instruction I-2894 :  PE Matmult out=[dt.float32@bank7_set+256:[[512, 128], [1, 256]]] in=[dt.bfloat16@timed_kernel/w_b_o1_1975_set+1792:[[4096, 128], [1, 256]], dt.bfloat16@timed_kernel/b_mixes_1333_set+256:[[2048, 128], [1, 128]]] start_tensor_calc=False stop_tensor_calc=False tile_size=(128, 128) tile_position=(0, 0)  layer=timed_kernel
E   Current Instruction I-2888 : DVE TensorTensor wait:S[pe1]>=83 out=[dt.float32@timed_kernel/b_x1_1342_set+1536:[[2048, 128], [1, 256]]] in=[dt.float32@bank7_set:[[512, 128], [1, 256]], dt.bfloat16@timed_kernel/a_y_114_set+512:[[1024, 128], [1, 256]]] op=AluOpType.add  update:S[dve1]++1 layer=timed_kernel
E   Prior WRITE AP: PhysicalAccessPattern(ap=[[512, 128], [1, 256]], offset=256, dtype=dt.float32, dynamic_ap_info=None, memref='bank7', memsetref='bank7_set', shape_register=None, bass_ap=None)
E   Current READ AP: PhysicalAccessPattern(ap=[[512, 128], [1, 256]], offset=0, dtype=dt.float32, dynamic_ap_info=None, memref='bank7', memsetref='bank7_set', shape_register=None, bass_ap=None)
E   Prior Instruction Traceback:
E     File "test_sim_stack_ditl_santa_persimmon.py", line 1161, in test_tile_stack_ditl_santa_persimmon
E       _rtest()
E     File "test_sim_stack_ditl_santa_persimmon.py", line 867, in test_tile_stack_ditl_santa_persimmon
E       _ret = tile_stack_ditl_santa_persimmon_kernel(tc, ins, outs)
E     File "src/main.py:24, in tile_stack_ditl_santa_persimmon_kernel
E       schedule__run(env)
E     File "src/schedule.py:8, in schedule__run
E       santa_layer__attention_half(env)
E     File "src/santa/layer.py:43, in santa_layer__attention_half
E       santa_out__run(env, m, x, (at["g_m"], at["b_m"]))
E     File "src/santa/out.py:21, in santa_out__run
E       last = nc.tensor.matmul(bank, m.mixes[:, k // 2, k % 2, :], ws[k // 2][:, k % 2, wide], start=False, stop=k == 15)
E   Current Instruction Traceback:
E     File "test_sim_stack_ditl_santa_persimmon.py", line 1161, in test_tile_stack_ditl_santa_persimmon
E       _rtest()
E     File "test_sim_stack_ditl_santa_persimmon.py", line 867, in test_tile_stack_ditl_santa_persimmon
E       _ret = tile_stack_ditl_santa_persimmon_kernel(tc, ins, outs)
E     File "src/main.py:24, in tile_stack_ditl_santa_persimmon_kernel
E       schedule__run(env)
E     File "src/schedule.py:8, in schedule__run
E       santa_layer__attention_half(env)
E     File "src/santa/layer.py:43, in santa_layer__attention_half
E       santa_out__run(env, m, x, (at["g_m"], at["b_m"]))
E     File "src/santa/out.py:25, in santa_out__run
E       added.append(s.dve.up(nc.vector.tensor_tensor(out=m.x1[:, wide], in0=bank, in1=x[:, half], op=common_types__ADD)))
E   (The other workers' errors are in this exception's `raised`, and on stderr.)
1 failed
~~~

The run went past b_attention and stopped in b_out with PsumBankConflict: PE instruction 1309 writes bank7 from column 256 while DVE reads columns 0 to 255. ln.second uses banks 0 to 3 later in that section. Does the check pass b_out once the last piece has a bank of its own?

The detector names DVE's add at santa/out.py line 25 reading bank7 columns 0 to 255 and PE's matmul at line 21 writing bank7 from column 256, with nothing between them. The change replaced four whole banks by PARTS, whose last two entries are (3, slice(0, 256)) and (3, slice(256, 512)), both in a.bank(4 + nb), thus bank 7. PE signals the first piece and goes straight on to the second, while DVE starts to read the first. The message counts this unordered pair as a conflict whether or not the bytes overlap. The patch keeps both pieces and puts the last in bank 0. There ln.second's transposes come later, behind the ready counts of DVE, which follow the add. The section already frees bank 0 at the final DVE and ACT counts.

~~~diff
--- a/src/santa/out.py
+++ b/src/santa/out.py
@@ -15,7 +15,7 @@
     ws = [env.stream.get(f"b_o{j}") for j in range(8)]
     with section(env, "b_out", 1) as s:
         for i, (nb, piece) in enumerate(PARTS):
-            bank, (wide, half) = a.bank(4 + nb)[:, piece], (within(whole, piece) for whole in part(nb))
+            bank, (wide, half) = a.bank((4, 5, 6, 7, 0)[i])[:, 0 : piece.stop - piece.start], (within(whole, piece) for whole in part(nb))
             bias.start(nc, bank, c.ones, m.brow, nb // 2, half)
             for k in range(16):
                 last = nc.tensor.matmul(bank, m.mixes[:, k // 2, k % 2, :], ws[k // 2][:, k % 2, wide], start=False, stop=k == 15)
~~~

The bank conflict in b_out should be gone. The outputs of SANTA and PERSIMMON then likely differ from the reference, because ln.first paces into bank 3 before pack_b.out copies the packed columns from it. A further race in the later SANTA feed-forward part is possible.

~~~text
tile_stack_ditl_santa_persimmon.py: 50 modules, 1850 lines
Relative error of output 0 in the simulator: 2.409e-03
Relative error of output 1 in the simulator: 3.122e+00
Relative error of output 2 in the simulator: 3.098e+00
E   AssertionError: relative error 3.121625e+00 > 2e-2 in output 1
E   assert 3.1216253476224853 < 0.02
1 failed
~~~

The race reports are gone and output 0 agrees within 2.409e-03, so the 512 and 256 column chunks aggregate well enough there; outputs 1 and 2 are off by about 3.1. ln.first paces in bank 3 over pack_b. This read is to show whether the split hid tiles are also indexed rightly.

~~~text
$ cat -n src/santa/ffn.py | sed -n '1,61p'
1	from src.common.groups import Groups
2	from src.common.section import section
3	from src.common.types import ACT, ADD
4	from src.santa import config as cfg
5	def up(env, m, g, part, bias, hold_pool=False):
6	    nc, a, h2s, hid = env.nc, env.arena, (m.h2s0, m.h2s1)[g], getattr(m, f"hid{g}{part}")
7	    ws = [env.stream.get(f"b_up{j}") for j in range(4)]
8	    with section(env, f"b_up{g}{part}", part % 2) as s:
9	        groups = Groups(env, s, (4, 5))
10	        for n in (2 * part, 2 * part + 1):
11	            def matmuls(bank):
12	                for k in range(cfg.KT):
13	                    last = nc.tensor.matmul(bank[:, 0:384], ws[k // 4][:, k % 4, n * 128 : (n + 1) * 128], h2s[:, :, k, :], start=k == 0, stop=k == cfg.KT - 1)
14	                return last
15	            out = hid[:, n % 2, :].rearrange("p (t s i) -> p s t i", t=3, s=8)
16	            gelu = lambda bank: [nc.scalar.activation(out, bank[:, 0:384].rearrange("p (s t i) -> p s t i", s=8, t=3), ACT.Gelu_apprx_tanh, bias=m.cols[:, bias + n : bias + n + 1])]
17	            groups.run(matmuls, (nc.scalar, s.act, gelu))
18	            if hold_pool and n == 0:
19	                nc.gpsimd.wait_ge(s.pe.sem, s.pe.n)
20	                env.stream.go(nc.tensor)
21	            s.free(s.act, a.psum[4 + n % 2])
22	        if g == 0 and part == 3:
23	            nc.scalar.preload_act_table(ACT.Exp)
24	        env.stream.go(nc.tensor)
25	        s.free(s.pe, h2s, *ws)
26	        s.free(s.act, hid, m.cols)
27	def down(env, m, g, nb):
28	    nc, a, hids = env.nc, env.arena, [getattr(m, f"hid{g}{i}") for i in range(4)]
29	    part = (m.part0, m.part1, m.part2, m.part0)[nb] if g else (m.part0, m.part1)[nb % 2]
30	    ws = [env.stream.get(f"b_down{j}") for j in range(4)]
31	    with section(env, f"b_down{g}{nb}", nb % 2) as s:
32	        groups = Groups(env, s, (6, 7) if nb % 2 == 0 else (7, 6))
33	        for t in range(3):
34	            def matmuls(bank):
35	                for k in range(cfg.HID):
36	                    last = nc.tensor.matmul(bank, hids[k // 2][:, k % 2, t * 128 : (t + 1) * 128], ws[k // 2][:, k % 2, nb * 512 : (nb + 1) * 512], start=k == 0, stop=k == cfg.HID - 1)
37	                return last
38	            groups.run(matmuls, (nc.scalar, s.act, lambda bank: [nc.scalar.copy(part[:, t, :], bank)]))
39	            s.free(s.act, a.psum[groups.banks[t % 2]])
40	        env.stream.go(nc.tensor)
41	        s.free(s.pe, *hids, *ws)
42	        s.free(s.act, part)
43	    return part
44	def add_up(env, m, g, nb, which, stats=None):
45	    nc, a, fold, rows = env.nc, env.arena, env.consts.fold, slice(64 * g, 64 * g + 48)
46	    z, ps, cols = getattr(m, f"z{nb}"), env.arena.bank(4 + nb % 2), slice(nb * 512, (nb + 1) * 512)
47	    y = getattr(m, f"y{nb}")
48	    with section(env, f"b_sum{g}{nb}", which) as s:
49	        for t in range(3):
50	            last = nc.tensor.matmul(ps[rows], fold[:, t, :], z[:, t, :], start=t == 0, stop=t == 2)
51	        if g == 0 and nb == 3:
52	            env.stream.go(nc.tensor)
53	        nc.vector.wait_ge(s.pe.sem, s.pe.up(last))
54	        n = s.dve.up(nc.vector.tensor_tensor(out=y[rows], in0=ps[rows], in1=m.x1[rows, cols], op=ADD))
55	        if stats is not None:
56	            nc.vector.wait_ge(s.dve.sem, n)
57	            s.dve.up(nc.vector.bn_stats(out=stats[rows, 6 * nb : 6 * nb + 6], in_=y[rows]))
58	            s.free(s.dve, stats)
59	        s.free(s.pe, z, fold)
60	        s.free(s.dve, y, m.x1, *a.banks(4 + nb % 2))
61	    return y[rows]
~~~

Which bank do pace, the transposes and the copies of ln.first and second use, and is bank 2 free for the pacing matmuls of ln.first?

~~~text
$ cat -n src/santa/ln.py | sed -n '1,37p'
1	from src.common import norm, warm
2	from src.common.section import section
3	from src.common.types import ACT, ADD, BF16, MUL
4	from src.santa import config as cfg
5	def halves(ap):
6	    return ap.rearrange("p k (g i) -> p g k i", g=2)[:, :, :, 0:48]
7	def first(env, m, x):
8	    nc, c, a = env.nc, env.consts, env.arena
9	    with section(env, "b_ln1") as s:
10	        ready = norm.normalise(nc, s, m.xn[:], norm.chunks(x), m.work, 3, cfg.EPS, c.minus_half, idle=warm.pace(env, 3))[-1]
11	        banks = norm.places(env, 0, 8)
12	        one, two = norm.turn(nc, s, banks, [m.xn[:, k:1024:8] for k in range(8)], c.ident[:], [ready] * 2)
13	        for i, (eng, up, n, lo, hi, copy) in enumerate(((nc.vector, s.dve, one, 0, 5, nc.vector.tensor_copy), (nc.scalar, s.act, two, 5, 8, nc.scalar.copy))):
14	            eng.wait_ge(s.pe.sem, n)
15	            src = halves(a.bank(i).bitcast(BF16)[:, 0 : (hi - lo) * 128].rearrange("p (k t) -> p k t", k=hi - lo))
16	            up.up(copy(m.xt[:, :, lo:hi, :], src))
17	        nc.scalar.preload_act_table(ACT.Exp)
18	        s.free(s.dve, x, m.xn, m.work, m.xt, c.minus_half, *a.banks(0))
19	        s.free(s.act, m.xt, *a.banks(0))
20	        s.free(s.pe, c.ident, m.xn, c.ones, c.blocks, *a.banks(2))
21	        s.free(s.pool, m.work, c.minus_half)
22	def second(env, m, s, cols, idle):
23	    nc, c, a = env.nc, env.consts, env.arena
24	    ready = norm.normalise(nc, s, m.xn2[:], norm.chunks(m.x1), m.work, 5, cfg.EPS, c.minus_half, idle=idle)
25	    banks = norm.places(env, 0, 16)
26	    for b, n in enumerate(norm.turn(nc, s, banks, [m.xn2[:, k * 128 : (k + 1) * 128] for k in range(16)], c.ident[:], ready)):
27	        eng = (nc.vector, nc.scalar)[b % 2]
28	        eng.wait_ge(s.pe.sem, n)
29	        for k in range(8 * (b // 2) + 5 * (b % 2), 8 * (b // 2) + (5, 8)[b % 2]):
30	            gain, bias = (m.cols[:, i + k : i + k + 1] for i in cols)
31	            out, src = m.h2[:, :, k, :], banks[k].rearrange("p (g i) -> p g i", g=2)[:, :, 0:48]
32	            if b % 2 == 0:
33	                s.dve.up(nc.vector.tensor_scalar(out=out, in0=src, scalar1=gain, scalar2=bias, op0=MUL, op1=ADD))
34	            else:
35	                s.act.up(nc.scalar.activation(out, src, ACT.Identity, bias=bias, scale=gain))
~~~

In which order do early, warm.up, ln.first and pack_b.out stand in the changed layer.py now?

~~~text
$ cat -n src/santa/layer.py | sed -n '1,50p'
1	from src.common import exchange, warm
2	from src.common.types import ALL
3	from src.ditl import layer as ditl
4	from src.persimmon import layer as persimmon
5	from src.persimmon import weights as persimmon_weights
6	from src.santa import attention, ffn, fold, ln, out, plan, qkv, weights
7	def load(env):
8	    env.santa = env.arena.table("b", plan.TABLE)
9	    env.pack_b = fold.load(env, env.santa)
10	    env.nc.vector.memset(env.santa.mixes[:], 0.0)
11	def early(env):
12	    nc, m = env.nc, env.santa
13	    env.pack_b.turn(nc, env.arena.bank(3), env.consts.ident)
14	    fold.bias(env, m)
15	    weights.out(env, range(4))
16	def attention_half(env):
17	    tc, m, x = env.tc, env.santa, env.ditl.y
18	    with tc.collective(replica_groups=ALL, shared_outs=[m.xs0[:], m.xs1[:], m.mixes[:]], sems=3) as cc:
19	        warm.up(env, 2, 7)
20	        ln.first(env, m, x)
21	        for slot, (g, xs) in enumerate(((1, m.xs1), (0, m.xs0))):
22	            exchange.gather(cc, slot, xs[:], m.xt[:, g], "R p k i -> S p R k i")
23	        env.pack_b.out(env.nc, m.cols[:], "b_q", "b_m")
24	        fold.bias_out(env, m)
25	        env.stream.hold()
26	        weights.out(env, range(4, 8))
27	        weights.up(env, (0, 1))
28	        out.load(env, m)
29	        persimmon.load(env)
30	        env.stream.hold()
31	        weights.up(env, (2, 3))
32	        persimmon_weights.keys(env)
33	        warm.up(env, 14, 3)
34	        qkv.later(env, m)
35	        qkv.keys(env, m)
36	        attention.run(env, m)
37	        for g, mix in ((1, m.mix1), (0, m.mix0)):
38	            exchange.scatter(cc, 2, m.mixes[:, :, :, 64 * g : 64 * g + 48], mix[:], "R p h (S i) -> S p R h i", wait=g == 0, acquire=m.mixes[:])
39	    warm.up(env, 16, 3)
40	    at = {name: env.pack_b.at[name][0] for name in env.pack_b.at}
41	    with tc.collective(replica_groups=ALL, shared_outs=[env.y0_all[:, :, :], m.h2s1[:]], sems=2) as cc:
42	        ditl.finish(env, cc, 1)
43	        out.run(env, m, x, (at["g_m"], at["b_m"]))
44	        exchange.gather(cc, 0, m.h2s1[:], m.h2[:, 1], "R p k i -> S p R k i")
45	    env.b_up = at["b_up"]
46	    persimmon.coefficients(env)
47	    persimmon.turn_keys(env)
48	    out.add_bias(env, m)
49	    warm.up(env, 4, 3)
50	def down(env, cc, slot, g, nb):
~~~

ffn.py lines 10 to 16 and 36 index the split hid tiles by n % 2 and k // 2 in agreement, and layer.py lines 13, 20 and 23 put the pacing of bank 3 between turn and out. Do outputs 1 and 2 agree once ln.first paces in bank 2?

Outputs 1 and 2 are off by about 3.1 while output 0 is right, so the fault lies behind the DITL block. layer.py line 13 transposes the packed SANTA columns into bank 3, and columns.py line 11 keeps a view of that bank until line 23, pack_b.out, copies it into cols. The change gave ln.first idle=warm.pace(env, 3) at ln.py line 10, and layer.py line 20 runs it in between. Its matmuls of ones and blocks overwrite the whole of bank 3. Tile orders these accesses, so no race is reported, but cols receives warm-up sums in place of biases and gains. Bank 2 is the other half of pair1, which the section already frees; the transposes of ln.first use banks 0 and 1.

~~~diff
--- a/src/santa/ln.py
+++ b/src/santa/ln.py
@@ -7,7 +7,7 @@
 def first(env, m, x):
     nc, c, a = env.nc, env.consts, env.arena
     with section(env, "b_ln1") as s:
-        ready = norm.normalise(nc, s, m.xn[:], norm.chunks(x), m.work, 3, cfg.EPS, c.minus_half, idle=warm.pace(env, 3))[-1]
+        ready = norm.normalise(nc, s, m.xn[:], norm.chunks(x), m.work, 3, cfg.EPS, c.minus_half, idle=warm.pace(env, 2))[-1]
         banks = norm.places(env, 0, 8)
         one, two = norm.turn(nc, s, banks, [m.xn[:, k:1024:8] for k in range(8)], c.ident[:], [ready] * 2)
         for i, (eng, up, n, lo, hi, copy) in enumerate(((nc.vector, s.dve, one, 0, 5, nc.vector.tensor_copy), (nc.scalar, s.act, two, 5, 8, nc.scalar.copy))):
~~~

The check should pass: the packed columns survive in bank 3 until pack_b.out, the pacing keeps its length and only changes its bank, and outputs 1 and 2 should agree with the reference within the limit, likely at an error close to that of output 0.

~~~text
tile_stack_ditl_santa_persimmon.py: 50 modules, 1850 lines
Relative error of output 0 in the simulator: 2.409e-03
Relative error of output 1 in the simulator: 4.773e-03
Relative error of output 2 in the simulator: 5.057e-03
1 passed
~~~

The fix was run again with one part left out at a time (lines of the changed kernel):
- src/santa/ln.py:10: needed; without it: E   AssertionError: relative error 3.121625e+00 > 2e-2 in output 1
- src/santa/out.py:18: needed; without it: E   concourse.bass_interp.WorkerRaceCondition: Worker process crashed during simulation: 1 (exit code 1), 2 (exit code 1), 3 (exit code 1), 4 (exit code 1), 5 (exit code 1), 6 (exit code 1), 7 (exit c
- src/santa/plan.py:23: needed; without it: E   concourse.bass_interp.WorkerRaceCondition: Worker process crashed during simulation: 1 (exit code 1), 2 (exit code 1), 3 (exit code 1), 4 (exit code 1), 5 (exit code 1), 6 (exit code 1), 7 (exit c

## Why

The change fails in three places. Rest.step in santa/qkv.py reads wf inside b_attention, while santa/plan.py kept p on bytes of wf, and nothing ordered ACT's write of b_p and PE's read of b_wf: the first run reported RaceCondition. With p and pt moved, the next run reported PsumBankConflict: PE wrote the last piece in bank7, unordered with DVE's read of the other piece. With the last piece in bank 0, outputs 1 and 2 were wrong until ln.first paced in bank 2; in bank 3 the pacing overwrote pack_b's columns before pack_b.out. The runs do not isolate whether pt had to move.

In these runs, p, the last piece and the pacing failed at places whose earlier contents were still to be read, and held elsewhere; before the change, p on wf's bytes held behind wf's last read.

Read before the verdict: src/common/section.py:1-26, src/common/warm.py:1-17, src/santa/attention.py:1-68, src/santa/plan.py:1-45, src/santa/layer.py:1-75, docs/trainium-docs/programming-models/02-tile.md:116-185, src/santa/fold.py:1-39, src/common/columns.py:1-15, lib/concourse/race_detector.pyi:1-80, src/santa/out.py:1-44.
